# Will this change to a Trainium2 kernel pass its check?

The kernel runs 3 model parts in a row (bertb, ebf, cerebras) on the 8 cores of one Trainium2 chip. It is written with Tile and Bass and kept as a source tree under src/, which a build step joins into one file. The check builds it, runs it in the instruction-level simulator with the race detector on, and compares the outputs with a reference. The source before the change passes.

## The change

~~~diff
--- a/src/bertb/ffn.py
+++ b/src/bertb/ffn.py
@@ -1,7 +1,7 @@
 from src.bertb.config import LOC, WIDE
 from src.bertb.plan import B_DOWN, B_O
 from src.common import stream
-from src.common.mm import accumulate, pair
+from src.common.mm import accumulate, pair, warm
 from src.common.types import ACT
 from src.common.vec import column
 COLS = (slice(0, 64), slice(64, WIDE))
@@ -29,6 +29,7 @@
             accumulate(nc, ps, [(t["ones"][:, 0:m], t["rows0"][:, B_O + 384 * b : B_O + 384 * b + 384])], start=False, stop=False)
     for w in wo:
         stream.arrived(nc.tensor, s, w)
+    warm(k, 1, 12)
     nc.tensor.wait_ge(s.rx["mix0a"], 16)
     nc.tensor.wait_ge(s.rx["mix0b"], 16)
     nc.tensor.wait_ge(s.pool, n.pool)
--- a/src/bertb/norms.py
+++ b/src/bertb/norms.py
@@ -1,6 +1,6 @@
 from src.bertb.config import EPS
 from src.common import norm, transpose
-from src.common.mm import cols, halves, pair
+from src.common.mm import cols, halves, pair, warm
 from src.common.types import ALU
 from src.common.vec import column
 def stats0(k, n, ps, shift):
@@ -28,6 +28,7 @@
     stats0(k, n._replace(dve=n.dve + 4, pool=n.pool + 2), x0, True)
     nc.scalar.wait_ge(s.dve, n.dve + 8)
     norm.normalize(nc, s, t["zhat0"][:], x0, t["stat"], 128, 0)
+    warm(k, 1, 5)
     nc.tensor.wait_ge(s.dve, n.dve + 4)
     transpose.to_psum(nc, s, k.arena, t["zhat1"], t["ident"], 120, (4, 5))
     outs = [t["x1T"][:, c, 64:184] for c in range(6)]
@@ -35,6 +36,7 @@
     transpose.out_dve(nc, s, k.arena, outs, gain, bias, 120, 4)
     nc.scalar.wait_ge(s.pe, n.pe + 2)
     transpose.out_act(nc, s, k.arena, outs, gain, bias, 120, 5)
+    warm(k, 1, 7)
     nc.tensor.wait_ge(s.act, n.act + 1)
     for c in range(3):
         op = nc.tensor.transpose(k.arena.bank16(6 + c // 2, 128, 128, 128 * (c % 2)), t["zhat0"][:, 128 * c : 128 * c + 128], t["ident"][:])
--- a/src/cerebras/mlp.py
+++ b/src/cerebras/mlp.py
@@ -1,7 +1,7 @@
 from src.cerebras.config import COLS, EPS, T
 from src.cerebras.plan import B_DOWN
 from src.common import exchange, norm, stream
-from src.common.mm import accumulate, cols
+from src.common.mm import accumulate, cols, warm
 from src.common.types import ACT, ALU, F32
 from src.common.vec import column
 BANKS = (0, 5, 6, 7)
@@ -19,6 +19,7 @@
         nc.vector.wait_ge(s.pool, n.pool + 2 * i + 2)
         rows = t["xhat4"][:, i, :].rearrange("p (r c) -> p r c", r=8)
         nc.vector.tensor_scalar(rows, t["row_all"][:, :, i, 0:COLS], col(norm.MEAN), col(norm.RSTD), ALU.subtract, ALU.mult).then_inc(s.dve, 1)
+        warm(k, 1, (14, 6)[i])
         nc.tensor.wait_ge(s.dve, dve + 2)
         src = lambda c: k.arena.bank16(BANKS[2 * i + (c >= ON_DVE)], 128, 128, 128 * (c - ON_DVE if c >= ON_DVE else c))
         for c in range(12):
@@ -76,6 +77,7 @@
     nc.tensor.wait_ge(s.act, n.act)
     bias = (t["ones"][:, 0:128], t["rows2"][:, B_DOWN : B_DOWN + COLS])
     accumulate(nc, ps, [(t["ident"][:], t["row_own"][:, i, 0:COLS]), bias], stop=False)
+    warm(k, 2, (8, 4)[i])
     nc.tensor.wait_ge(s.rx["sum2" + "ab"[i]], 16)
     accumulate(nc, ps, [(t["ident"][:], t["sum_all"][:, r, i, :]) for r in range(8)], start=False).then_inc(s.pe, 1)
     nc.vector.wait_ge(s.pe, n.pe + 1)
--- a/src/cerebras/out.py
+++ b/src/cerebras/out.py
@@ -1,7 +1,7 @@
 from src.cerebras.config import COLS, head_a
 from src.cerebras.plan import B_O
 from src.common import exchange, stream
-from src.common.mm import accumulate
+from src.common.mm import accumulate, warm
 from src.common.types import F32
 def emit(k, n):
     nc, s, t = k.nc, k.s, k.t
@@ -11,6 +11,7 @@
     for i in range(2):
         accumulate(nc, bank(i), [(t["ident"][:], t["xs2"][:, i, :]), (t["ones"][:, 0:128], t["rows2"][:, B_O : B_O + COLS])], stop=False)
     stream.arrived(nc.tensor, s, w)
+    warm(k, 7, 8)
     for i in range(2):
         nc.tensor.wait_ge(s.rx["mix2a" if i == 0 else "mix2b"], 16)
         heads = [(t["mix_all"][:, 2 * j + i, 128:256], w.tensor[:, 3 * j + 1, :]) for j in range(4)]
--- a/src/cerebras/project.py
+++ b/src/cerebras/project.py
@@ -1,7 +1,7 @@
 from src.cerebras.config import SCALE, T
 from src.cerebras.plan import B_V
 from src.common import stream
-from src.common.mm import accumulate, cols
+from src.common.mm import accumulate, cols, warm
 from src.common.types import ACT, ALU
 from src.common.vec import column
 def gains(k, n):
@@ -25,6 +25,7 @@
         accumulate(nc, k.arena.bank(bank + a, 128, T), [(w.tensor[:, c, 128 * a : 128 * a + 128], t["hT"][:, c, :]) for c in range(12)]).then_inc(s.pe, 1)
 def emit(k, n):
     nc, s, t = k.nc, k.s, k.t
+    warm(k, 7, 14)
     nc.tensor.wait_ge(s.dve, n.dve)
     nc.tensor.wait_ge(s.act, n.act)
     bk, bq = cols(t["vec"], column("cerebras_b_k"), 2), cols(t["vec"], column("cerebras_b_q"), 2)
--- a/src/common/mm.py
+++ b/src/common/mm.py
@@ -4,6 +4,9 @@
         if after and i == 0:
             op.wait_op(after[0], after[1], "sem-ge")
     return op
+def warm(k, bank, n):
+    for _ in range(n):
+        k.nc.tensor.matmul(k.arena.bank(bank, 128, 512), k.t["ident"][:], k.t["ones"][:], start=True, stop=True)
 def pair(arena, bank, m):
     return arena.bank(bank, m, 1024).rearrange("p (b x) -> p b x", b=2)[:, :, 0:384]
 def halves(ap):
--- a/src/ebf/attend.py
+++ b/src/ebf/attend.py
@@ -65,10 +65,8 @@
     accumulate(nc, ps, [(t["probT"][:, h % 2, g, :], t["value_all"][:, g, HEAD * h : HEAD * h + HEAD]) for g in range(6)]).then_inc(att["av"], 1)
 def emit(k, n):
     nc, s, att, t = k.nc, k.s, k.s.att, k.t
-    nc.tensor.wait_ge(s.act, n.act)
-    nc.vector.memset(t["prob"][96:128], 0.0).then_inc(s.dve, 1)
-    nc.scalar.wait_ge(s.dve, n.dve + 1)
-    nc.tensor.wait_ge(s.dve, n.dve + 1)
+    nc.tensor.wait_ge(s.act, n.act - 5)
+    nc.scalar.wait_ge(s.pool, n.pool - 2)
     score(k, n, 0)
     score(k, n, 1)
     exponential(k, n, 0)
@@ -77,29 +75,32 @@
             exponential(k, n, h + 1)
         if h + 2 < HEADS:
             score(k, n, h + 2)
-        if h == 1:
-            conv.taps(k, n.pe, n.dve + 1, 0, 7)
+        if h == 0:
+            nc.tensor.wait_ge(s.dve, n.dve - 9)
+        elif h == 1:
+            nc.tensor.wait_ge(s.act, n.act)
+            conv.taps(k, n.pe, n.dve, 0, 7)
         elif h == 3:
-            conv.taps(k, n.pe + 2, n.dve + 2, 1, 7)
+            conv.taps(k, n.pe + 2, n.dve + 1, 1, 7)
         elif h == 5:
-            conv.taps(k, n.pe + 3, n.dve + 3, 2, 7)
+            conv.taps(k, n.pe + 3, n.dve + 2, 2, 7)
         elif h == 7:
-            conv.project(k, n.pe + 4, n.dve + 4, 0, 7)
+            conv.project(k, n.pe + 4, n.dve + 3, 0, 7)
         turn(k, n, h)
         copy(k, n, h)
         if h == 8:
-            nc.tensor.wait_ge(s.dve, n.dve + 7)
+            nc.tensor.wait_ge(s.dve, n.dve + 6)
         if h:
             product(k, n, h - 1)
     product(k, n, HEADS - 1)
     sums = t["max_sum"][:, 12:24]
     nc.vector.wait_ge(att["ex"], ATT["ex"] + HEADS)
     nc.vector.reciprocal(sums, sums).then_inc(s.dve, 1)
-    nc.vector.wait_ge(s.dve, n.dve + 8)
+    nc.vector.wait_ge(s.dve, n.dve + 7)
     nc.vector.wait_ge(att["av"], ATT["av"] + HEADS)
     mix = k.arena.bank(6, LOC, 768).rearrange("p (h e) -> p h e", h=HEADS)
     each = sums.unsqueeze(2).broadcast_to([LOC, HEADS, HEAD])
     nc.vector.tensor_tensor(t["mixn"][0:LOC, :].rearrange("p (h e) -> p h e", h=HEADS), mix, each, ALU.mult).then_inc(s.dve, 1)
-    conv.project(k, n.pe + 6, n.dve + 9, 1, 5)
-    return n._replace(pe=n.pe + 7, dve=n.dve + 12)
+    conv.project(k, n.pe + 6, n.dve + 8, 1, 5)
+    return n._replace(pe=n.pe + 7, dve=n.dve + 11)
 
--- a/src/ebf/gate.py
+++ b/src/ebf/gate.py
@@ -18,7 +18,7 @@
         if h % 6 == 0:
             stream.arrived(nc.tensor, s, w)
         if i < 4:
-            nc.tensor.wait_ge(s.dve, n.dve)
+            nc.tensor.wait_ge(s.dve, n.dve - 6)
             nc.tensor.wait_ge(s.act, n.act)
         ps, free = k.arena.bank(i % 4, 128, LOC), (s.act, n.act + i - 3) if i >= 4 else None
         weights = lambda c: w.tensor[:, c, 128 * (h % 6) : 128 * (h % 6) + 128]
@@ -29,6 +29,7 @@
     return n._replace(pe=n.pe + 26, act=n.act + 24, dve=n.dve + 5, pool=n.pool + 1)
 def sum_channels(k, n):
     k.nc.tensor.wait_ge(k.s.act, n.act + 12)
+    k.nc.tensor.wait_ge(k.s.dve, n.dve)
     ones = k.t["ones"][:, 0:128]
     accumulate(k.nc, k.arena.bank(4, 128, LOC), [(ones, k.t["uT"][:, c, :]) for c in range(12)]).then_inc(k.s.pe, 1)
 def everywhere(stat):
--- a/src/ebf/hand.py
+++ b/src/ebf/hand.py
@@ -1,5 +1,5 @@
 from src.common import exchange, norm
-from src.common.mm import halves
+from src.common.mm import halves, warm
 from src.ebf.config import EPS
 def emit(k, n):
     nc, s, t = k.nc, k.s, k.t
@@ -12,6 +12,7 @@
     nc.vector.wait_ge(s.act, n.act)
     norm.stats(nc, s, n.dve, n.pool, halves(x), t["stat"], m, 0, EPS, t["par"], shift=False)
     norm.apply(nc, s, n.dve + 3, n.pool + 2, t["xhat3"][:], x, t["stat"], m, 0)
+    warm(k, 1, 8)
     nc.tensor.wait_ge(s.dve, n.dve + 4)
     for c in range(6):
         op = nc.tensor.transpose(k.arena.bank16(0, 128, m, m * c), t["xhat3"][:, 128 * c : 128 * c + 128], t["ident"][0:m, 0:m])
--- a/src/ebf/mlp.py
+++ b/src/ebf/mlp.py
@@ -1,5 +1,5 @@
 from src.common import norm, stream, transpose
-from src.common.mm import accumulate, cols, halves, pair
+from src.common.mm import accumulate, cols, halves, pair, warm
 from src.common.types import ACT
 from src.common.vec import column
 from src.ebf.config import D, EPS, OWN
@@ -12,6 +12,7 @@
     norm.apply(nc, s, n.dve + 3, n.pool + 2, halves(t["xhat2"][:]), x, t["stat"], OWN, 0)
     nc.scalar.wait_ge(s.dve, n.dve + 4)
     nc.scalar.copy(halves(t["x2"][:]), x).then_inc(s.act, 1)
+    warm(k, 2, 8)
     nc.tensor.wait_ge(s.dve, n.dve + 4)
     transpose.to_psum(nc, s, k.arena, t["xhat2"], t["ident"], OWN, (0, 1))
     outs = [t["h2T"][:, c, :] for c in range(6)]
--- a/src/ebf/norm_in.py
+++ b/src/ebf/norm_in.py
@@ -1,5 +1,5 @@
 from src.common import norm, transpose
-from src.common.mm import cols, halves
+from src.common.mm import cols, halves, warm
 from src.common.vec import column
 from src.ebf.config import EPS, LOC
 def emit(k, n):
@@ -8,6 +8,7 @@
     nc.vector.wait_ge(s.dve, n.dve)
     norm.stats(nc, s, n.dve, n.pool, halves(x), t["stat"], LOC, 16, EPS, t["par"], shift=False)
     norm.apply(nc, s, n.dve + 3, n.pool + 2, t["xhat"][:], x, t["stat"], LOC, 16)
+    warm(k, 5, 16)
     nc.tensor.wait_ge(s.dve, n.dve + 4)
     transpose.to_psum(nc, s, k.arena, t["xhat"], t["ident"], LOC, (0, 1))
     nc.vector.wait_ge(s.pe, n.pe + 1)
--- a/src/ebf/plan.py
+++ b/src/ebf/plan.py
@@ -28,8 +28,8 @@
             ("rows1", [128, 2304], BF16, 0),
             ("mixn", [128, D], BF16, 4608),
             ("mixT1", [128, 6, LOC], BF16, 6144),
-            ("aT", [128, 12, LOC], BF16, 9632),
-            ("uT", [128, 12, LOC], BF16, 12512),
+            ("aT", [128, 12, LOC], BF16, 9600),
+            ("uT", [128, 12, LOC], BF16, 12480),
             ("cT", [128, 12, LOC], BF16, 15392),
             ("sq", [128, 12, LOC], BF16, 18272),
             ("mean_g", [128, LOC], F32, 21152),
--- a/src/ebf/taps.py
+++ b/src/ebf/taps.py
@@ -22,10 +22,12 @@
     k.nc.gpsimd.tensor_copy(k.t["sel"][:, 0:OWN].rearrange("p (g q) -> p g q", g=3), own(k.t["ident"][0:LOC, 0:LOC])).then_inc(k.s.pool, 1)
     return n._replace(pool=n.pool + 5)
 def late_pads(k, n):
+    k.nc.gpsimd.memset(k.t["prob"][96:128], 0.0).then_inc(k.s.pool, 1)
     k.nc.gpsimd.wait_ge(k.s.dve, n.dve)
+    k.nc.gpsimd.wait_ge(k.s.pool, n.pool + 1)
     for name in ("mT", "hid1T"):
         k.nc.gpsimd.memset(k.t[name][:, :, OWN:], 0.0).then_inc(k.s.pool, 1)
-    return n._replace(pool=n.pool + 2)
+    return n._replace(pool=n.pool + 3)
 def diagonals(k, out, first, taps):
     t, shape = k.t, [128, taps, 128]
     for c in range(12):
~~~

## Review

The diff moves aT from 9632 to 9600 and uT from 12512 to 12480 in src/ebf/plan.py, adds warm matmuls on several banks, and moves the prob memset to gpsimd. This look asks which tiles src/ebf/plan.py places next to aT and uT and where prob, mT and hid1T lie.

~~~text
$ cat -n src/ebf/plan.py | sed -n '1,75p'
1	from concourse import bass
2	from src.bertb import plan as before
3	from src.common import arena as A
4	from src.common.stream import Unit, by_chunks
5	from src.common.types import BF16, F32
6	from src.ebf.config import D, LOC, MID, OWN
7	PE_NORM = before.PE_END
8	PE_KEYS = PE_NORM + 2
9	PE_VALUES = PE_KEYS + 6
10	PE_GATE = PE_VALUES + 2
11	PE_QUERIES = PE_GATE + 26
12	PE_SCALE = PE_QUERIES + 6
13	PE_ATTEND = PE_SCALE + 1
14	PE_PROJECT = PE_ATTEND + 7
15	PE_MERGE = PE_PROJECT + 8
16	PE_NORM_M = PE_MERGE + 4
17	PE_UP = PE_NORM_M + 2
18	PE_DOWN = PE_UP + 12
19	PE_HAND = PE_DOWN + 1
20	PE_END = PE_HAND + 1
21	B_V, B_MERGE, B_DOWN = 0, 768, 1536
22	PB = 1552
23	def tensors(arena):
24	    diagonals = A.table(arena, A.DIAG, A.WORK, [("dg7", [128, 12, 7, 128], BF16, 0), ("dg3", [128, 12, 3, 128], BF16, 21504)])
25	    return diagonals | A.table(
26	        arena, A.WORK, A.END,
27	        [
28	            ("rows1", [128, 2304], BF16, 0),
29	            ("mixn", [128, D], BF16, 4608),
30	            ("mixT1", [128, 6, LOC], BF16, 6144),
31	            ("aT", [128, 12, LOC], BF16, 9632),
32	            ("uT", [128, 12, LOC], BF16, 12512),
33	            ("cT", [128, 12, LOC], BF16, 15392),
34	            ("sq", [128, 12, LOC], BF16, 18272),
35	            ("mean_g", [128, LOC], F32, 21152),
36	            ("var_g", [LOC, 2], F32, 21632),
37	            ("diag_g", [LOC, LOC], F32, 27840),
38	            ("gated", [128, 12, MID], BF16, 22112),
39	            ("pairT", [128, 12, MID], BF16, 24576),
40	            ("mT", [128, 12, 128], BF16, 15392),
41	            ("ones_f", [128, 128], F32, 27328),
42	            ("prob", [128, 2, D], BF16, 29344),
43	            ("probT", [128, 2, 6, 128], BF16, 32416),
44	            ("key_all", [128, 8, 6, OWN], BF16, 35648),
45	            ("value_all", [128, 6, D], BF16, 44864),
46	            ("xhat", [LOC, D], BF16, 54080),
47	            ("haT", [128, 6, LOC], BF16, 55616),
48	            ("hgT", [128, 6, LOC], BF16, 57056),
49	            ("key_own", [128, 6, OWN], BF16, 58496),
50	            ("value_own", [OWN, D], BF16, 59648),
51	            ("qT", [128, 6, 128], BF16, 61184),
52	            ("x2", [OWN, D], BF16, 65792),
53	            ("xhat2", [OWN, D], BF16, 67328),
54	            ("h2T", [128, 6, OWN], BF16, 68864),
55	            ("hid1T", [128, 12, 128], BF16, 18464),
56	            ("y1", [OWN, D], BF16, 61184),
57	            ("hand_all", [128, 8, 6, 32], BF16, 62720),
58	            ("max_sum", [LOC, 24], F32, 28320),
59	            ("sel", [LOC, 128], BF16, 27040),
60	            ("ha_own", [128, 6, 128], BF16, 68672),
61	            ("xhat3", [32, D], BF16, 54080),
62	            ("hand_own", [128, 6, 32], BF16, 58496),
63	        ],
64	    )
65	def units(ins, pbpad, pid):
66	    w = lambda name, c0, c1: ins[f"ebf_w_{name}"][:, c0:c1].rearrange("(k p) n -> p k n", p=128)
67	    rows = lambda name, r0, r1: ins[f"ebf_w_{name}"][r0:r1, :].rearrange("(k p) n -> p k n", p=128)
68	    out = [
69	        Unit("ebf_k", [128, 6, D], by_chunks(w("k", 0, D), 3), PE_VALUES),
70	        Unit("ebf_v", [128, 6, D], by_chunks(w("v", 0, D), 3), PE_GATE),
71	    ]
72	    for b, done in ((2, 6), (3, 12), (0, 19), (1, 26)):
73	        out.append(Unit(f"ebf_in{b}", [128, 6, D], by_chunks(w("in", D * b, D * b + D), 3), PE_GATE + done))
74	    out.append(Unit("ebf_q", [128, 6, D], by_chunks(w("q", 0, D), 3), PE_SCALE))
75	    for b in range(2):
~~~

Lines 25-33 of src/ebf/plan.py place mixT1 at 6144, aT at 9600 after the change, uT at 12480 and cT at 15392; line 2 imports src.bertb plan as the earlier phase. This look follows that import: which tiles does src/bertb/plan.py place in the bytes near 9600 to 9632, and in the ranges of prob and probT?

~~~text
$ cat -n src/bertb/plan.py | sed -n '1,75p'
1	from concourse import bass
2	from src.bertb.config import D, HALF, LOC, T, WIDE
3	from src.common import arena as A
4	from src.common.stream import Unit, by_chunks
5	from src.common.types import BF16, F32
6	PAD = T + 8
7	def tensors(arena):
8	    first = [
9	        ("xs", [128, 10, D], BF16, 0),
10	        ("xT", [128, 6, PAD], BF16, 15360),
11	        ("wkqv", [128, 3, 6, 192], BF16, 30816),
12	        ("ka", [128, T], BF16, 42336),
13	        ("kb", [128, T], BF16, 44896),
14	        ("qa", [128, T], BF16, 47456),
15	        ("qbn", [64, PAD], BF16, 50016),
16	        ("qb", [128, 8 * HALF], BF16, 52608),
17	        ("vab", [128, 10, 2, 128], BF16, 54080),
18	        ("recv", [128, 8, WIDE], BF16, 59200),
19	        ("rows0", [128, 2112], BF16, 62272),
20	        ("own", [120, 2, D], BF16, 67136),
21	        ("gm_bm", [120, 2, D], BF16, 70208),
22	        ("pm", [128, 8], F32, 73280),
23	        ("nm", [128, 16], BF16, 73312),
24	        ("y0a", [128, 384], BF16, 73568),
25	        ("y0b", [120, D], BF16, 75104),
26	    ]
27	    over_xs = [
28	        ("pt", [128, 4, 512], BF16, 0),
29	        ("mixa", [64, PAD], BF16, 4096),
30	        ("send", [128, 8, LOC], BF16, 6688),
31	        ("rinv", [64, 512], F32, 9632),
32	        ("kept", [64, 2, 480], F32, 11680),
33	    ]
34	    ffn = [
35	        ("zhat0", [128, 384], BF16, 15360),
36	        ("zhat1", [120, D], BF16, 16896),
37	        ("x1T", [128, 6, WIDE], BF16, 18432),
38	        ("hidT", [128, 24, WIDE], BF16, 20736),
39	        ("tmp0", [128, 384], F32, 15360),
40	        ("gm_bm0", [128, 2, 384], BF16, 33024),
41	        ("tmp1", [120, D], F32, 29952),
42	    ]
43	    return A.table(arena, A.WORK, A.END, first + over_xs + ffn)
44	PE_PROJECT, PE_VEC, PE_ATTEND, PE_OUT, PE_NORM, PE_UP, PE_DOWN, PE_END = 0, 16, 19, 22, 24, 28, 52, 57
45	ATT = {"sc": 32, "mx": 32, "nm": 16, "rw": 16, "rc": 5, "st": 50, "ex": 50, "av": 50, "mv": 5}
46	B_KQV, B_O, B_DOWN = 0, 576, 1344
47	def units(ins):
48	    wo, up, down = ins["bertb_w_o"], ins["bertb_w_up"], ins["bertb_w_down"]
49	    lo, hi = slice(0, 64), slice(64, 128)
50	    out = []
51	    for h in range(2):
52	        a = bass.AP(wo, 128 * h * D, [[D, 64], [192 * D, 4], [1, D]])
53	        b = bass.AP(wo, 64 * D, [[D, 64], [192 * D, 4], [1, D]])
54	        out.append(Unit(f"bertb_wo{h}", [128, 4, D], [(lo, a), (hi, b)], PE_NORM))
55	    for b in range(4):
56	        src = up[:, 768 * b : 768 * b + 768].rearrange("(k p) n -> p k n", p=128)
57	        out.append(Unit(f"bertb_up{b}", [128, 6, 768], by_chunks(src, 3), PE_UP + 6 * b + 6))
58	    for b in range(4):
59	        src = down[768 * b : 768 * b + 768, :].rearrange("(k p) n -> p k n", p=128)
60	        out.append(Unit(f"bertb_down{b}", [128, 6, D], by_chunks(src, 3), PE_DOWN + b + 1 + b // 3))
61	    return out
~~~

Lines 28-41 of src/bertb/plan.py put send at 6688 with rinv following at 9632, and hidT at 20736 and tmp1 at 29952 near prob (29344 to 32416). Whether send reaches past 9600 hangs on LOC. This look asks for the sizes LOC, WIDE and OWN and for the lines that use send, prob, tmp1 and late_pads.

~~~text
$ grep -rnE '^(LOC|WIDE|OWN|T|HALF|MID|D)\b.*=|^[A-Z, ]+ = |"send"\]|"prob"\]|"tmp1"\]|late_pads|"aT"\]|\.warm|sum_channels' src
src/ebf/config.py:1:D = 768
src/ebf/config.py:2:HEADS = 12
src/ebf/config.py:3:HEAD = 64
src/ebf/config.py:4:WIN = 40
src/ebf/config.py:5:LOC = 3 * WIN
src/ebf/config.py:6:NEAR = 34
src/ebf/config.py:7:MID = 3 * NEAR
src/ebf/config.py:8:OWN = 96
src/ebf/config.py:9:CH = 1536
src/ebf/config.py:10:TAPS = 7
src/ebf/config.py:11:EPS = 1e-5
src/ebf/output.py:2:SENDS = 3
src/ebf/gate.py:6:ORDER = tuple(range(12, 24)) + tuple(range(12))
src/ebf/gate.py:13:            sum_channels(k, n)
src/ebf/gate.py:27:        dst = t["uT"][:, h - 12, :] if h >= 12 else t["aT"][:, h, :]
src/ebf/gate.py:30:def sum_channels(k, n):
src/ebf/plan.py:22:PB = 1552
src/ebf/conv.py:15:    a = t["aT"][:, chunks, :].rearrange("p c (g q) -> p c g q", g=3)[:, :, :, 3:37]
src/ebf/taps.py:24:def late_pads(k, n):
src/ebf/attend.py:35:        out=t["prob"][0:LOC, h % 2, :], in_=k.arena.bank(2 * (h % 2), LOC, 768), func=ACT.Exp, bias=t["max_sum"][:, h : h + 1],
src/ebf/attend.py:45:        op = nc.tensor.transpose(k.arena.bank16(4 + h % 2, 128, 128, 128 * g), t["prob"][:, h % 2, 128 * g : 128 * g + 128], t["ident"][:])
src/ebf/attend.py:69:    nc.vector.memset(t["prob"][96:128], 0.0).then_inc(s.dve, 1)
src/schedule.py:83:    n = taps.late_pads(k, n)
src/common/norm.py:2:MEAN, VAR, RSTD, SHIFT = 12, 13, 14, 15
src/common/norm.py:3:REGION = 16
src/common/arena.py:2:BASE = 16512
src/common/arena.py:3:SLOT = 9216
src/common/arena.py:5:CONST = BASE + N_SLOT * SLOT
src/common/arena.py:7:DIAG = CONST + CONST_BYTES
src/common/arena.py:9:WORK = DIAG + DIAG_BYTES
src/common/arena.py:10:END = 229344
src/common/arena.py:11:BANK = 512
src/common/exchange.py:3:ARRIVED = 16
src/common/sems.py:15:ATT = ("sc", "mx", "nm", "rw", "rc", "st", "ex", "av", "mv")
src/common/sems.py:16:RX = ("mix0a", "mix0b", "key0", "key1", "val0", "val1", "hand", "seg2", "mix2a", "mix2b", "row2a", "row2b", "sum2a", "sum2b", "out0", "out1", "out2a", "out2b")
src/common/sems.py:17:FIRST = ("pid", "wk", "wq", "wv", "x0", "x1", "x2", "x3", "x4", "vec", "row", "rows0", "xpad", "own", "bcast", "bcast0", "pbpad", "row1", "row2", "vec2", "xs2", "ebf_bias0", "ebf_bias1")
src/common/types.py:7:ALU = mybir.AluOpType
src/common/types.py:8:ACT = mybir.ActivationFunctionType
src/common/types.py:9:AX = mybir.AxisListType
src/common/vec.py:2:COLUMNS = [
(85 lines in all)
~~~

The grep gave ebf LOC as 3 * 40 and OWN as 96, showed late_pads called at line 83 of src/schedule.py, and cut off its list, so send, tmp1 and bertb LOC were not shown. This look follows that call: what order of phases leads to late_pads, gate and attend?

~~~text
$ cat -n src/schedule.py | sed -n '38,117p'
38	        store(tc, outs, dram, t)
39	def bertb(k, pid):
40	    nc, s, t = k.nc, k.s, k.t
41	    n = Counts()
42	    consts.load_id(nc, s, t)
43	    load.first_act(k)
44	    load.first_sync(k)
45	    n = consts.emit(nc, s, n, t)
46	    load.first_pool(k)
47	    load.rows_sync(k)
48	    load.own_sync(k, pid)
49	    vec.load(nc, s, k.ins, t["vec_rows"])
50	    cer_load.columns(k, pid)
51	    ebf_load.position_bias(k)
52	    stream.load(nc, s, [u for u in k.u.values() if u.after <= bertb_plan.PE_OUT])
53	    n = project.frames(k, n)
54	    n = project.emit(k, n)
55	    n = project.half_of_b(k, n)
56	    n = vec.transpose(nc, s, n, k.arena, t["vec_rows"], t["ident"], t["vec"], 0)
57	    n = taps.gate(k, n)
58	    n = attend.emit(k, n)
59	    n = attend.send_a(k, n)
60	    attend.send_b(k)
61	    n = ffn.pads(k, n)
62	    load.late_sync(k)
63	    ebf_load.rows(k, n.pool)
64	    n = taps.merge(k, n)
65	    n = ffn.project(k, n)
66	    stream.load(nc, s, [u for u in k.u.values() if bertb_plan.PE_OUT < u.after <= ebf_plan.PE_ATTEND])
67	    n = norms.norm_a(k, n)
68	    before_up = n
69	    ffn.up(k, n)
70	    n = ffn.down(k, before_up)
71	    n = norms.norm_m1(k, n, bertb_plan.PE_END - 1)
72	    return taps.select(k, n)
73	def ebf(k, n, pid):
74	    n = norm_in.emit(k, n)
75	    n = ebf_project.keys(k, n)
76	    n = ebf_project.values(k, n)
77	    ebf_project.send(k, n)
78	    n = norms.norm_m0(k, n, bertb_plan.PE_END)
79	    output.send(k, n)
80	    n = gate.up(k, n)
81	    n = ebf_project.queries(k, n)
82	    n = gate.scale(k, n)
83	    n = taps.late_pads(k, n)
84	    n = ebf_attend.emit(k, n)
85	    n = cer_load.zero(k, n)
86	    cer_load.rows(k, n, pid)
87	    stream.load(k.nc, k.s, [u for u in k.u.values() if u.after > ebf_plan.PE_ATTEND])
88	    n = merge.project(k, n)
89	    n = merge.emit(k, n)
90	    n = mlp.norm_m(k, n)
91	    before_up = n
92	    mlp.up(k, n)
93	    n = mlp.down(k, before_up)
94	    n = hand.emit(k, n)
95	    ebf_output.send(k, n)
96	    exchange.collect(k, "out0", output.SENDS)
97	    return n
98	def cerebras(k, n, pid):
99	    n = cer_load.masks(k, n)
100	    cer_load.residual(k, pid)
101	    n = cer_project.gains(k, n)
102	    n = cer_project.emit(k, n)
103	    n = cer_attend.emit(k, n)
104	    n = cer_out.emit(k, n)
105	    n = cer_mlp.norm_m(k, n)
106	    exchange.collect(k, "out1", ebf_output.SENDS)
107	    n = cer_mlp.up(k, n)
108	    n = cer_mlp.down(k, n)
109	    for i in range(2):
110	        n = cer_mlp.total(k, n, i)
111	        cer_output.send(k, n, i)
112	    for i in range(2):
113	        exchange.collect(k, "out2" + "ab"[i], 1)
114	    exchange.leave(k, 14, output.SENDS + ebf_output.SENDS + 2)
115	def store(tc, outs, dram, t):
116	    nc = tc.nc
117	    with tc.If(nc.partition_id() == 0):
~~~

src/schedule.py lines 58-60 run attend.emit, send_a and send_b ahead of ffn.pads; lines 74-84 run gate.up, queries, scale, late_pads and ebf_attend in that order, with no byte layout shown. This look follows send_a and the tile send of src/bertb/plan.py: who writes it, what reads it, and what waits for that read?

~~~text
$ cat -n src/bertb/attend.py | sed -n '118,185p'
118	    nc.tensor.wait_ge(s.act, n.act)
119	    nc.tensor.wait_ge(s.dve, n.dve)
120	    nc.tensor.wait_ge(s.pool, 12)
121	    nc.scalar.preload_act_table_set("natural_log_exp_and_others")
122	    nc.scalar.wait_ge(s.pe, n.pe)
123	    nc.vector.wait_ge(s.pe, n.pe)
124	    nc.vector.memset(k.t["mixa"][:, T:], 0.0)
125	    for c in range(3):
126	        for half in HALVES[2 * c : 2 * c + 2]:
127	            run(k, (score, *half))
128	        project.values(k, n, c)
129	    turn(k, 0, 0)
130	    turn(k, 0, 1)
131	    row_copy(k, 0)
132	    for half in HALVES[6:EARLY]:
133	        run(k, (score, *half))
134	    nc.tensor.wait_ge(s.act, n.act + 3)
135	    n = n._replace(pe=n.pe + 3, act=n.act + 3)
136	    for c in range(len(CHUNKS)):
137	        turned(k, c, 0)
138	        turned(k, c, 1)
139	        for i in range(N_KEY):
140	            exponential(k, c, i)
141	            if i == 1 and c:
142	                inverse(k, n, c - 1)
143	                mix(k, n, c - 1)
144	            for item in ahead(c, i):
145	                run(k, item)
146	            product(k, c, i)
147	            if i + 2 < N_KEY:
148	                turned(k, c, i + 2)
149	        if c + 1 < len(CHUNKS):
150	            row_copy(k, c + 1)
151	    inverse(k, n, c)
152	    mix(k, n, c)
153	    return n._replace(act=n.act + 2 * len(CHUNKS), dve=n.dve + 4)
154	def send_a(k, n):
155	    nc, s, t = k.nc, k.s, k.t
156	    nc.gpsimd.wait_ge(s.att["mv"], 3)
157	    nc.gpsimd.wait_ge(s.pool, n.pool)
158	    send = t["send"][0:64]
159	    nc.gpsimd.tensor_copy(send[:, :, 0:64], t["mixa"][:, 0:SEG0].rearrange("p (r q) -> p r q", r=8)).then_inc(s.pool, 1)
160	    segs = windows(t["mixa"], SEG0 - 4, 40).rearrange("p (g r) q -> p g r q", g=3)
161	    nc.gpsimd.tensor_copy(send[:, :, 64:].rearrange("p r (g q) -> p g r q", g=3), segs).then_inc(s.pool, 1)
162	    nc.gpsimd.wait_ge(s.pool, n.pool + 2)
163	    scatter(k, slice(0, 64), "mix0a")
164	    return n._replace(pool=n.pool + 2)
165	def send_b(k):
166	    k.nc.gpsimd.wait_ge(k.s.att["mv"], len(CHUNKS))
167	    scatter(k, slice(64, 128), "mix0b")
168	def scatter(k, rows, sem):
169	    t = k.t
170	    exchange.scatter(k, t["recv"][rows, :, 0:LOC], t["send"][rows].rearrange("p r q -> p (r q)"), sem, "R p (S f) -> S p R f")
~~~

Lines 159-170 of src/bertb/attend.py fill send rows 0:64 to its end on gpsimd and hand all of send to exchange.scatter; no wait for the end of that read is printed. LOC is still unread. This look follows exchange.scatter: how does src/common/exchange.py read the source, and which semaphore tells the sender that the read is over?

~~~text
$ cat -n src/common/exchange.py | sed -n '1,60p'
1	from concourse import replica_groups as groups
2	N_CORE = 8
3	ARRIVED = 16
4	def scatter(k, out, in_, sem, pattern):
5	    k.nc.gpsimd.remote_dma_broadcast_einops(out, in_, remote_sem=k.s.rx[sem], local_sem=k.s.tx, rearrange=pattern)
6	def gather(k, out, in_, sem, pattern, **sizes):
7	    k.nc.gpsimd.remote_dma_broadcast_einops(out, in_, remote_sem=k.s.rx[sem], local_sem=k.s.tx, repeat=pattern, sizes=sizes or None)
8	def arms(k):
9	    for arm in k.nc.gpsimd.switch_core_id(n=128):
10	        rank = arm.logical % N_CORE
11	        phys = groups.logical_to_physical_core_id(arm.logical - rank)
12	        to = type(arm.pa).from_phys(phys)
13	        mask = groups.get_dma_mask_from_physical(arm.pa.phys, phys)
14	        def send(out, in_, sem):
15	            k.nc.gpsimd.remote_dma(
16	                out_ap=out, in_ap=in_, remote_sem=k.s.rx[sem], local_sem=k.s.sent, pid=to.pnc, routing_id=to.rid, dma_engine_mask=mask
17	            )
18	        yield rank, send
19	def collect(k, sem, count):
20	    for arm in k.nc.gpsimd.switch_core_id(n=128):
21	        if arm.logical % N_CORE == 0:
22	            k.nc.gpsimd.wait_ge(k.s.rx[sem], count * sum(engines(r) for r in range(N_CORE)))
23	    k.nc.gpsimd.nop().then_inc(k.s.done, 1)
24	def leave(k, broadcasts, sends):
25	    for arm in k.nc.gpsimd.switch_core_id(n=128):
26	        k.nc.gpsimd.wait_ge(k.s.sent, engines(arm.logical % N_CORE) * sends)
27	    k.nc.gpsimd.wait_ge(k.s.tx, ARRIVED * broadcasts)
28	def engines(rank):
29	    return 16 if rank < 4 else 8
~~~

The printed lines 159-170 of src/bertb/attend.py leave the writer of the reused bytes open: src/ebf/gate.py was in the diff and the grep showed aT picked as a destination at its line 27. This look asks what engine writes aT, in which order after uT, and which waits stand ahead of that write.

~~~text
$ cat -n src/ebf/gate.py | sed -n '1,65p'
1	from src.common import stream
2	from src.common.mm import accumulate, cols
3	from src.common.types import ACT, ALU
4	from src.common.vec import column
5	from src.ebf.config import CH, EPS, LOC
6	ORDER = tuple(range(12, 24)) + tuple(range(12))
7	SUM_AT, VAR_AT = 13, 20
8	def up(k, n):
9	    nc, s, t = k.nc, k.s, k.t
10	    bias = cols(t["vec"], column("ebf_b_in"), 24)
11	    for i, h in enumerate(ORDER):
12	        if i == SUM_AT:
13	            sum_channels(k, n)
14	            center(k, n)
15	        if i == VAR_AT:
16	            variance(k, n)
17	        w = k.u[f"ebf_in{h // 6}"]
18	        if h % 6 == 0:
19	            stream.arrived(nc.tensor, s, w)
20	        if i < 4:
21	            nc.tensor.wait_ge(s.dve, n.dve)
22	            nc.tensor.wait_ge(s.act, n.act)
23	        ps, free = k.arena.bank(i % 4, 128, LOC), (s.act, n.act + i - 3) if i >= 4 else None
24	        weights = lambda c: w.tensor[:, c, 128 * (h % 6) : 128 * (h % 6) + 128]
25	        accumulate(nc, ps, [(weights(c), t["hgT"][:, c, :]) for c in range(6)], after=free).then_inc(s.pe, 1)
26	        nc.scalar.wait_ge(s.pe, n.pe + i + 1 + (i >= SUM_AT) + (i >= VAR_AT))
27	        dst = t["uT"][:, h - 12, :] if h >= 12 else t["aT"][:, h, :]
28	        nc.scalar.activation(out=dst, in_=ps, func=ACT.Gelu_apprx_tanh, bias=bias[h]).then_inc(s.act, 1)
29	    return n._replace(pe=n.pe + 26, act=n.act + 24, dve=n.dve + 5, pool=n.pool + 1)
30	def sum_channels(k, n):
31	    k.nc.tensor.wait_ge(k.s.act, n.act + 12)
32	    ones = k.t["ones"][:, 0:128]
33	    accumulate(k.nc, k.arena.bank(4, 128, LOC), [(ones, k.t["uT"][:, c, :]) for c in range(12)]).then_inc(k.s.pe, 1)
34	def everywhere(stat):
35	    return stat.unsqueeze(1).broadcast_to([128, 12, LOC])
36	def center(k, n):
37	    nc, s, t = k.nc, k.s, k.t
38	    nc.vector.wait_ge(s.pe, n.pe + SUM_AT + 1)
39	    nc.vector.tensor_scalar(t["mean_g"][:], k.arena.bank(4, 128, LOC), 1.0 / CH, None, ALU.mult).then_inc(s.dve, 1)
40	    nc.vector.wait_ge(s.dve, n.dve + 1)
41	    nc.vector.tensor_tensor(t["cT"][:], t["uT"][:], everywhere(t["mean_g"][:]), ALU.subtract).then_inc(s.dve, 1)
42	    nc.vector.wait_ge(s.dve, n.dve + 2)
43	    nc.vector.tensor_tensor(t["sq"][:], t["cT"][:], t["cT"][:], ALU.mult).then_inc(s.dve, 1)
44	def variance(k, n):
45	    nc, s, t = k.nc, k.s, k.t
46	    nc.tensor.wait_ge(s.dve, n.dve + 3)
47	    var = k.arena.bank(5, LOC, 1)
48	    accumulate(nc, var, [(t["sq"][:, c, :], t["ones"][:, 0:1]) for c in range(12)]).then_inc(s.pe, 1)
49	    nc.vector.wait_ge(s.pe, n.pe + VAR_AT + 2)
50	    nc.vector.tensor_scalar(t["var_g"][:, 0:1], var, 1.0 / CH, EPS, ALU.mult, ALU.add).then_inc(s.dve, 1)
51	    nc.gpsimd.wait_ge(s.dve, n.dve + 4)
52	    nc.gpsimd.tensor_tensor(t["var_g"][:, 1:2], t["var_g"][:, 0:1], t["par"][0:LOC, 4:5], ALU.pow).then_inc(s.pool, 1)
53	    nc.vector.wait_ge(s.pool, n.pool + 1)
54	    nc.vector.tensor_scalar(t["diag_g"][:], t["ident"][0:LOC, 0:LOC], t["var_g"][:, 1:2], None, ALU.mult).then_inc(s.dve, 1)
55	def scale(k, n):
56	    nc, s, t = k.nc, k.s, k.t
57	    nc.tensor.wait_ge(s.dve, n.dve)
58	    accumulate(nc, k.arena.bank(4, 128, LOC), [(t["ones_f"][0:LOC, :], t["diag_g"][:])]).then_inc(s.pe, 1)
59	    nc.vector.wait_ge(s.pe, n.pe + 1)
60	    nc.vector.tensor_tensor(t["cT"][:], t["cT"][:], everywhere(k.arena.bank(4, 128, LOC)), ALU.mult).then_inc(s.dve, 1)
61	    gain, bias = cols(t["vec"], column("ebf_g_s"), 12), cols(t["vec"], column("ebf_b_s"), 12)
62	    nc.vector.wait_ge(s.dve, n.dve + 1)
63	    nc.scalar.wait_ge(s.dve, n.dve + 1)
64	    for c in range(7):
65	        nc.vector.tensor_scalar(t["uT"][:, c, :], t["cT"][:, c, :], gain[c], bias[c], ALU.mult, ALU.add).then_inc(s.dve, 1)
~~~

Line 5 of src/common/exchange.py has the scatter count its local end on s.tx, waited for at line 27 in leave; line 28 of src/ebf/gate.py has ACT write aT from step 12, with no printed wait on s.tx. This look follows s.tx and LOC: which other lines wait on s.tx or on rx, and what is bertb LOC?

~~~text
$ grep -rnE '\btx\b|wait_ge\(.*rx\[|^[A-Z0-9_, ]*(LOC|WIDE|SEG0)[A-Z0-9_, ]* = |exchange\.(scatter|gather)\(|after=.*rx\[|def norm_m0' src
src/ebf/config.py:5:LOC = 3 * WIN
src/ebf/hand.py:7:    nc.gpsimd.wait_ge(s.tx, 96)
src/ebf/hand.py:10:    exchange.gather(k, k.dram["y1_all"][:, :], x, "seg2", "R p f -> S (R p) f")
src/ebf/hand.py:22:    exchange.gather(k, t["hand_all"][:].rearrange("p r c q -> p r (c q)"), t["hand_own"][:].rearrange("p c q -> p (c q)"), "hand", "R p f -> S p R f")
src/ebf/project.py:46:    nc.gpsimd.wait_ge(s.tx, 32)
src/ebf/project.py:52:        exchange.gather(k, to, mine, f"key{i}", "R p f -> S p R f")
src/ebf/project.py:57:        exchange.gather(k, t["value_all"][:, :, part], t["value_own"][:, part], f"val{i}", "R (g i) f -> S (R i) g f", g=6)
src/ebf/attend.py:22:        nc.tensor.wait_ge(s.rx[f"key{h // 6}"], 16)
src/ebf/attend.py:61:        nc.tensor.wait_ge(s.rx[f"val{h // 6}"], 16)
src/common/exchange.py:5:    k.nc.gpsimd.remote_dma_broadcast_einops(out, in_, remote_sem=k.s.rx[sem], local_sem=k.s.tx, rearrange=pattern)
src/common/exchange.py:7:    k.nc.gpsimd.remote_dma_broadcast_einops(out, in_, remote_sem=k.s.rx[sem], local_sem=k.s.tx, repeat=pattern, sizes=sizes or None)
src/common/exchange.py:22:            k.nc.gpsimd.wait_ge(k.s.rx[sem], count * sum(engines(r) for r in range(N_CORE)))
src/common/exchange.py:27:    k.nc.gpsimd.wait_ge(k.s.tx, ARRIVED * broadcasts)
src/common/sems.py:12:    tx: object
src/common/sems.py:29:        tx=new("tx"),
src/cerebras/mlp.py:16:        nc.vector.wait_ge(s.rx["row2" + "ab"[i]], 16)
src/cerebras/mlp.py:70:        exchange.scatter(k, t["sum_all"][:, :, i, :], t["part"][:, i, :], "sum2" + "ab"[i], "R p (S c) -> S p R c")
src/cerebras/mlp.py:79:    nc.tensor.wait_ge(s.rx["sum2" + "ab"[i]], 16)
src/cerebras/project.py:10:    nc.vector.wait_ge(s.rx["hand"], 16)
src/cerebras/project.py:11:    nc.scalar.wait_ge(s.rx["hand"], 16)
src/cerebras/attend.py:38:        exchange.gather(k, t["mix_all"][:, :, part], t["mix_own"][:, part], sem, "R p f -> S p R f")
src/cerebras/load.py:37:    k.nc.sync.wait_ge(k.s.rx["seg2"], 16)
src/cerebras/out.py:15:        nc.tensor.wait_ge(s.rx["mix2a" if i == 0 else "mix2b"], 16)
src/cerebras/out.py:24:        exchange.gather(k, t["row_all"][:, :, i, :].bitcast(F32), t["row_own"][:, i, :].bitcast(F32), "row2" + "ab"[i], "R p f -> S p R f")
src/bertb/config.py:10:SEG0 = 512
src/bertb/config.py:11:LOC = 64 + SEGS * WIN
src/bertb/config.py:13:WIDE = 64 + 128
src/bertb/ffn.py:32:    nc.tensor.wait_ge(s.rx["mix0a"], 16)
src/bertb/ffn.py:33:    nc.tensor.wait_ge(s.rx["mix0b"], 16)
src/bertb/attend.py:170:    exchange.scatter(k, t["recv"][rows, :, 0:LOC], t["send"][rows].rearrange("p r q -> p (r q)"), sem, "R p (S f) -> S p R f")
src/bertb/norms.py:63:def norm_m0(k, n, pe):
~~~

src/ebf/project.py line 46 has gpsimd wait for s.tx 32, and the grep shows LOC as 64 + SEGS * WIN, values unprinted. Whether that wait reaches ACT before aT is written is open, since gate now waits for n.dve - 6. This look follows norm_m0, two calls before gate.up: what order do its gpsimd, DVE and ACT steps carry?

~~~text
$ cat -n src/bertb/norms.py | sed -n '1,80p'
1	from src.bertb.config import EPS
2	from src.common import norm, transpose
3	from src.common.mm import cols, halves, pair
4	from src.common.types import ALU
5	from src.common.vec import column
6	def stats0(k, n, ps, shift):
7	    nc, s, stat = k.nc, k.s, k.t["stat"]
8	    nc.vector.bn_stats(out=stat[:, 0:6], in_=ps).then_inc(s.dve, 1)
9	    nc.vector.wait_ge(s.dve, n.dve + 1)
10	    nc.vector.tensor_copy(stat[0:64, 6:12], stat[64:128, 0:6]).then_inc(s.dve, 1)
11	    nc.vector.wait_ge(s.dve, n.dve + 2)
12	    two = stat[0:64, 0:12].rearrange("p (a b) -> p a b", a=2)
13	    nc.vector.bn_aggr(out=stat[0:64, norm.MEAN : norm.VAR + 1], in_=two).then_inc(s.dve, 1)
14	    norm.rstd(nc, s, n.dve + 3, n.pool, stat, 64, 0, EPS, k.t["par"])
15	    if shift:
16	        norm.shift_op(nc, s, n.pool + 2, stat, 64, 0)
17	    nc.vector.wait_ge(s.pool, n.pool + 2 + shift)
18	    last = norm.SHIFT if shift else norm.RSTD
19	    nc.vector.tensor_copy(stat[64:128, norm.MEAN : last + 1], stat[0:64, norm.MEAN : last + 1]).then_inc(s.dve, 1)
20	def norm_a(k, n):
21	    nc, s, t = k.nc, k.s, k.t
22	    gain, bias = cols(t["vec"], column("bertb_g_a"), 6), cols(t["vec"], column("bertb_b_a"), 6)
23	    x1, x0 = pair(k.arena, 2, 120), k.arena.bank(0, 128, 384)
24	    nc.vector.wait_ge(s.pe, n.pe - 1)
25	    norm.stats(nc, s, n.dve, n.pool, x1, t["stat"], 120, 16, EPS, t["par"], shift=False)
26	    norm.apply(nc, s, n.dve + 3, n.pool + 2, halves(t["zhat1"][:]), x1, t["stat"], 120, 16)
27	    nc.vector.wait_ge(s.pe, n.pe)
28	    stats0(k, n._replace(dve=n.dve + 4, pool=n.pool + 2), x0, True)
29	    nc.scalar.wait_ge(s.dve, n.dve + 8)
30	    norm.normalize(nc, s, t["zhat0"][:], x0, t["stat"], 128, 0)
31	    nc.tensor.wait_ge(s.dve, n.dve + 4)
32	    transpose.to_psum(nc, s, k.arena, t["zhat1"], t["ident"], 120, (4, 5))
33	    outs = [t["x1T"][:, c, 64:184] for c in range(6)]
34	    nc.vector.wait_ge(s.pe, n.pe + 1)
35	    transpose.out_dve(nc, s, k.arena, outs, gain, bias, 120, 4)
36	    nc.scalar.wait_ge(s.pe, n.pe + 2)
37	    transpose.out_act(nc, s, k.arena, outs, gain, bias, 120, 5)
38	    nc.tensor.wait_ge(s.act, n.act + 1)
39	    for c in range(3):
40	        op = nc.tensor.transpose(k.arena.bank16(6 + c // 2, 128, 128, 128 * (c % 2)), t["zhat0"][:, 128 * c : 128 * c + 128], t["ident"][:])
41	        if c:
42	            op.then_inc(s.pe, 1)
43	    for b in range(2):
44	        nc.vector.wait_ge(s.pe, n.pe + 3 + b)
45	        for c in ((0, 1), (2,))[b]:
46	            for half in range(2):
47	                src = k.arena.bank16(6 + b, 128, 64, 128 * (c % 2) + 64 * half)
48	                chunk = c + 3 * half
49	                nc.vector.tensor_scalar(t["x1T"][:, chunk, 0:64], src, gain[chunk], bias[chunk], ALU.mult, ALU.add).then_inc(s.dve, 1)
50	    return n._replace(dve=n.dve + 17, pool=n.pool + 5, act=n.act + 4, pe=n.pe + 4)
51	def norm_m1(k, n, pe):
52	    nc, s, t = k.nc, k.s, k.t
53	    ps = pair(k.arena, 6, 120)
54	    nc.vector.wait_ge(s.first["bcast"], 32)
55	    nc.vector.wait_ge(s.pe, pe)
56	    norm.stats(nc, s, n.dve, n.pool, ps, t["stat"], 120, 16, EPS, t["par"], shift=False)
57	    nc.vector.wait_ge(s.dve, n.dve + 3)
58	    scale(k, n._replace(dve=n.dve + 3, pool=n.pool + 2), halves(t["tmp1"][:]), ps, halves(t["gm_bm"][:, 0, :]), t["stat"][0:120, 16:32])
59	    nc.vector.scalar_tensor_tensor(
60	        t["y0b"][:], t["tmp1"][:], t["stat"][0:120, 16 + norm.RSTD : 17 + norm.RSTD], t["gm_bm"][:, 1, :], ALU.mult, ALU.add
61	    ).then_inc(s.dve, 1)
62	    return n._replace(dve=n.dve + 5, pool=n.pool + 2)
63	def norm_m0(k, n, pe):
64	    nc, s, t = k.nc, k.s, k.t
65	    ps = k.arena.bank(4, 128, 384)
66	    nc.vector.wait_ge(s.first["bcast0"], 64)
67	    nc.vector.wait_ge(s.pe, pe)
68	    stats0(k, n, ps, False)
69	    nc.vector.wait_ge(s.dve, n.dve + 4)
70	    scale(k, n._replace(dve=n.dve + 4, pool=n.pool + 2), t["tmp0"][:], ps, t["gm_bm0"][:, 0, :], t["stat"][:, 0:16])
71	    rstd = t["stat"][:, norm.RSTD : norm.RSTD + 1]
72	    nc.vector.scalar_tensor_tensor(t["y0a"][:], t["tmp0"][:], rstd, t["gm_bm0"][:, 1, :], ALU.mult, ALU.add).then_inc(s.dve, 1)
73	    return n._replace(dve=n.dve + 6, pool=n.pool + 2)
74	def scale(k, n, tmp, ps, gain, stat):
75	    nc, s = k.nc, k.s
76	    nc.vector.scalar_tensor_tensor(tmp, ps, stat[:, norm.MEAN : norm.MEAN + 1], gain, ALU.subtract, ALU.mult).then_inc(s.dve, 1)
77	    nc.vector.wait_ge(s.dve, n.dve + 1)
78	    nc.vector.wait_ge(s.pool, n.pool)
~~~

norm_m0 (lines 63-73) adds six DVE counts, reads bank 4 and puts no step on ACT, so n.dve - 6 drops all six of its DVE steps, among them those that follow its gpsimd steps. Windows of 40 with g=3 (bertb/attend.py 160-161) make LOC 184. This look follows line 46 of src/ebf/project.py: does anything after the s.tx wait reach PE or ACT before aT is written?

~~~text
$ cat -n src/ebf/project.py | sed -n '1,80p'
1	from src.common import exchange, stream
2	from src.common.mm import accumulate, cols, pair
3	from src.common.types import ACT, ALU
4	from src.common.vec import column
5	from src.ebf.config import D, LOC, OWN, own
6	from src.ebf.plan import B_V
7	def keys(k, n):
8	    nc, s, t = k.nc, k.s, k.t
9	    w = k.u["ebf_k"]
10	    stream.arrived(nc.tensor, s, w)
11	    nc.tensor.wait_ge(s.dve, n.dve - 3)
12	    nc.tensor.wait_ge(s.act, n.act - 3)
13	    bias = cols(t["vec"], column("ebf_b_k"), 6)
14	    for m in range(6):
15	        free = (s.act if m % 2 else s.dve, (n.act if m % 2 else n.dve) + m // 2) if m >= 2 else None
16	        ps = k.arena.bank(2 + m % 2, 128, LOC)
17	        accumulate(nc, ps, [(w.tensor[:, c, 128 * m : 128 * m + 128], t["haT"][:, c, :]) for c in range(6)], after=free).then_inc(s.pe, 1)
18	        dst = t["key_own"][:, m, :].rearrange("p (g q) -> p g q", g=3)
19	        if m % 2:
20	            nc.scalar.wait_ge(s.pe, n.pe + m + 1)
21	            nc.scalar.activation(out=dst, in_=own(ps), func=ACT.Identity, bias=bias[m]).then_inc(s.act, 1)
22	        else:
23	            nc.vector.wait_ge(s.pe, n.pe + m + 1)
24	            nc.vector.tensor_scalar(dst, own(ps), bias[m], None, ALU.add).then_inc(s.dve, 1)
25	    return n._replace(pe=n.pe + 6, dve=n.dve + 3, act=n.act + 3)
26	def values(k, n):
27	    nc, s, t = k.nc, k.s, k.t
28	    w = k.u["ebf_v"]
29	    stream.arrived(nc.tensor, s, w)
30	    nc.tensor.wait_ge(s.first["row1"], 48)
31	    nc.vector.tensor_copy(t["ha_own"][:, :, 0:OWN].rearrange("p c (g q) -> p c g q", g=3), t["haT"][:].rearrange("p c (g q) -> p c g q", g=3)[:, :, :, 4:36]).then_inc(s.dve, 1)
32	    nc.tensor.wait_ge(s.dve, n.dve + 1)
33	    nc.tensor.wait_ge(s.pool, n.pool)
34	    for b in range(2):
35	        ps = pair(k.arena, 6, 128)[:, b]
36	        part = slice(384 * b, 384 * b + 384)
37	        accumulate(nc, ps, [(t["ones"][:, 0:128], t["rows1"][:, B_V + 384 * b : B_V + 384 * b + 384])], stop=False)
38	        accumulate(nc, ps, [(t["ha_own"][:, c, :], w.tensor[:, c, part]) for c in range(6)], start=False).then_inc(s.pe, 1)
39	    nc.vector.wait_ge(s.pe, n.pe + 1)
40	    nc.vector.tensor_copy(t["value_own"][:, 0:384], pair(k.arena, 6, OWN)[:, 0]).then_inc(s.dve, 1)
41	    nc.scalar.wait_ge(s.pe, n.pe + 2)
42	    nc.scalar.copy(t["value_own"][:, 384:], pair(k.arena, 6, OWN)[:, 1]).then_inc(s.act, 1)
43	    return n._replace(pe=n.pe + 2, dve=n.dve + 2, act=n.act + 1)
44	def send(k, n):
45	    nc, s, t = k.nc, k.s, k.t
46	    nc.gpsimd.wait_ge(s.tx, 32)
47	    for i in range(2):
48	        nc.gpsimd.wait_ge(s.dve, n.dve - 3 + i)
49	        nc.gpsimd.wait_ge(s.act, n.act - 3 + 2 * i)
50	        part = slice(3 * i, 3 * i + 3)
51	        to, mine = t["key_all"][:, :, part].rearrange("p r m q -> p r (m q)"), t["key_own"][:, part].rearrange("p m q -> p (m q)")
52	        exchange.gather(k, to, mine, f"key{i}", "R p f -> S p R f")
53	    nc.gpsimd.wait_ge(s.dve, n.dve)
54	    nc.gpsimd.wait_ge(s.act, n.act)
55	    for i in range(2):
56	        part = slice(384 * i, 384 * i + 384)
57	        exchange.gather(k, t["value_all"][:, :, part], t["value_own"][:, part], f"val{i}", "R (g i) f -> S (R i) g f", g=6)
58	def queries(k, n):
59	    nc, s, t = k.nc, k.s, k.t
60	    w = k.u["ebf_q"]
61	    stream.arrived(nc.tensor, s, w)
62	    bias = cols(t["vec"], column("ebf_b_q"), 6)
63	    for m in range(6):
64	        ps, free = k.arena.bank(6 + m % 2, 128, LOC), (s.act, n.act + m - 1) if m >= 2 else None
65	        accumulate(nc, ps, [(w.tensor[:, c, 128 * m : 128 * m + 128], t["haT"][:, c, :]) for c in range(6)], after=free).then_inc(s.pe, 1)
66	        nc.scalar.wait_ge(s.pe, n.pe + m + 1)
67	        nc.scalar.activation(out=t["qT"][:, m, 0:LOC], in_=ps, func=ACT.Identity, bias=bias[m], scale=0.125).then_inc(s.act, 1)
68	    return n._replace(pe=n.pe + 6, act=n.act + 6)
~~~

src/ebf/project.py lines 46-57 follow the s.tx wait with gpsimd sends; of their semaphores, rx key and val are awaited by PE at src/ebf/attend.py 22 and 61, which run after gate; values (26-43) ends earlier. What remains is whether rx mix0a and mix0b, awaited by PE in ffn.py 32-33, already order the local read of send. This look asks where the library defines the broadcast's completion and its two semaphores.

~~~text
$ grep -rnE 'remote_dma_broadcast|local_sem.*(source|read|sent|complete|done|finish)|remote_sem.*(arriv|written|complete|done)' lib/concourse
(library or docs, not printed)
~~~

The grep points to lib/concourse/bass.py line 811 for the broadcast's definition. This look asks whether line 811 onward makes the local or the remote semaphore the sign that the source has been read.

~~~text
$ cat -n lib/concourse/bass.py | sed -n '805,872p'
(library or docs, not printed)
~~~

Lines 811-846 of lib/concourse/bass.py pass the two semaphores on separately and do not say which ends the source read, so that stays open. The weighing is of send against aT, with the attend, bank and prob hazards set beside it: does the check report a data race on the 32 bytes at 9600?

## Verdict

1. The change moves aT from 9632 to 9600 and uT from 12512 to 12480, and lowers gate's PE wait to n.dve - 6.
2. norm_m0 adds six DVE counts (norms.py 63-73), so hgT's earlier DVE writers stay covered. Its bank 4 is not one of gate's banks 0-3; the added wait guards bank 4 in sum_channels. tmp0 is 15360 to 16896; uT now ends at 12480 + 12*120*2 = 15360, so those two no longer overlap.
3. send starts at 6688 and spans 8*184*2 = 2944 bytes, to 9632. aT chunk 0 now covers send's last 32 bytes, columns of slot 7.
4. The scatter reads send and counts s.tx; gpsimd waits for 32 at ebf/project.py 46. Before, that reached ACT through norm_m0's gpsimd power, DVE and gate's n.dve wait.
5. Now ACT writes aT chunk 0 at step 12, while the restored n.dve wait is in sum_channels at step 13. The printed PE and ACT waits before step 12 carry nothing after the s.tx wait. PE's mix0 waits tell of arrivals here; likely they do not end this core's read for slot 7.
6. prob: gpsimd passed variance's DVE wait (gate.py 51) before late_pads, which likely orders tmp1 and hidT.
7. Open: scale's tail, attend's n.dve - 9 and n.act - 5, the warm banks, the library's completion rule. Step 5 weighs most: a data race.

Forecast: data race.

## The check

~~~text
tile_stack_bertb_ebf_cerebras.py: 42 modules, 1976 lines
E   concourse.bass_interp.WorkerRaceCondition: Worker process crashed during simulation: 1 (exit code 1), 2 (exit code 1), 3 (exit code 1), 4 (exit code 1), 5 (exit code 1), 6 (exit code 1), 7 (exit code 1), 8 (exit code 1)
E   Worker 1 raised bass_rust.RaceCondition: Single-core race (core 0)
E   WRITE(timed_kernel/aT_138) without proper synchronization with prior op READ(timed_kernel/send_123) that updates tx to 16, but this WRITE only waited on tx >= 0. The prior op reads the source of core 0's remote-DMA group 0: 7 of 8 directions arrived; core 0 semaphore 145: arrival value 2, this WRITE is ordered after 16; core 1 semaphore 145: arrival value 4, this WRITE is ordered after 0; core 7 semaphore 145: arrival value 6, this WRITE is ordered after 0; core 4 semaphore 145: arrival value 6, this WRITE is ordered after 0; core 2 semaphore 145: arrival value 6, this WRITE is ordered after 0; core 6 semaphore 145: arrival value 6, this WRITE is ordered after 0; core 3 semaphore 145: arrival value 6, this WRITE is ordered after 0 (semaphore values counted in increments since the start of the program).
E   Prior Instruction I-1167 :  PL RemoteDMABroadcastHostgenTriggerAnt out=[dt.bfloat16@timed_kernel/recv_113_set:[[1536, 64], [192, 8], [1, 184]]] in=[dt.bfloat16@timed_kernel/send_123_set:[[1472, 64], [1, 1472]]] contiguous_bytes=368 remote_sem=145 remote_sem_name=rx_mix0a local_sem_update=SyncUpdate(sync_type='semaphore', id=163, ant_name='tx', update_mode='sem-add-imm', update_value=16, update_reg=None) src_stride_d=368 src_stride_i=262144 src_stride_j=0 dst_stride_s=384 dst_stride_i=262144 dst_stride_j=0 dim_i=64 dim_j=1 dst_shared=False cce=0 cce_dtype=0 replica_group_size=8 port_peer_only=False  layer=timed_kernel
E   Current Instruction I-2790 : ACT Activation wait:S[pe]>=80 out=[dt.bfloat16@timed_kernel/aT_138_set:[[1440, 128], [1, 120]]] in=[dt.float32@psum_set:[[4096, 128], [1, 120]], dt.float32@timed_kernel/vec_97_set+60:[[384, 128], [1, 1]], 1, 0] func=ActivationFunctionType.Gelu_apprx_tanh  update:S[act]++1 layer=timed_kernel
E   Prior READ AP: PhysicalAccessPattern(ap=[[1472, 64], [1, 184]], offset=1288, dtype=dt.bfloat16, dynamic_ap_info=None, memref='timed_kernel/send_123', memsetref='timed_kernel/send_123_set', shape_register=None, bass_ap=None)
E   Current WRITE AP: PhysicalAccessPattern(ap=[[1440, 128], [1, 120]], offset=0, dtype=dt.bfloat16, dynamic_ap_info=None, memref='timed_kernel/aT_138', memsetref='timed_kernel/aT_138_set', shape_register=None, bass_ap=None)
E   Shadow view of prior READ:536
E   Shadow view of current WRITE:1303
E   Prior Instruction Traceback:
E     File "test_sim_stack_bertb_ebf_cerebras.py", line 1161, in test_tile_stack_bertb_ebf_cerebras
E       _rtest()
E     File "test_sim_stack_bertb_ebf_cerebras.py", line 867, in test_tile_stack_bertb_ebf_cerebras
E       _ret = tile_stack_bertb_ebf_cerebras_kernel(tc, ins, outs)
E     File "src/main.py:15, in tile_stack_bertb_ebf_cerebras_kernel
E       schedule__run(tc, ins, outs)
E     File "src/schedule.py:35, in schedule__run
E       n = schedule__bertb(k, pid)
E     File "src/schedule.py:59, in schedule__bertb
E       n = bertb_attend__send_a(k, n)
E     File "src/bertb/attend.py:163, in bertb_attend__send_a
E       bertb_attend__scatter(k, slice(0, 64), "mix0a")
E     File "src/bertb/attend.py:170, in bertb_attend__scatter
E       common_exchange__scatter(k, t["recv"][rows, :, 0:bertb_config__LOC], t["send"][rows].rearrange("p r q -> p (r q)"), sem, "R p (S f) -> S p R f")
E     File "src/common/exchange.py:5, in common_exchange__scatter
E       k.nc.gpsimd.remote_dma_broadcast_einops(out, in_, remote_sem=k.s.rx[sem], local_sem=k.s.tx, rearrange=pattern)
E     File "concourse/bass.py", line 830, in remote_dma_broadcast_einops
E   Current Instruction Traceback:
E     File "test_sim_stack_bertb_ebf_cerebras.py", line 1161, in test_tile_stack_bertb_ebf_cerebras
E       _rtest()
E     File "test_sim_stack_bertb_ebf_cerebras.py", line 867, in test_tile_stack_bertb_ebf_cerebras
E       _ret = tile_stack_bertb_ebf_cerebras_kernel(tc, ins, outs)
E     File "src/main.py:15, in tile_stack_bertb_ebf_cerebras_kernel
E       schedule__run(tc, ins, outs)
E     File "src/schedule.py:36, in schedule__run
E       n = schedule__ebf(k, n, pid)
E     File "src/schedule.py:80, in schedule__ebf
E       n = ebf_gate__up(k, n)
E     File "src/ebf/gate.py:28, in ebf_gate__up
E       nc.scalar.activation(out=dst, in_=ps, func=common_types__ACT.Gelu_apprx_tanh, bias=bias[h]).then_inc(s.act, 1)
E   caused by RuntimeError: in instruction I-2790: OpDebugInfo(OpDebugInfoData { op_name: None, tensorizer_id: None, filename: Some("tile_stack_bertb_ebf_cerebras.py"), lineno: Some(1483), bass_funcname: Some("ebf_gate__up"), kernel_name: Some("test_tile_stack_bertb_ebf_cerebras:timed_kernel"), 
E   (The other workers' errors are in this exception's `raised`, and on stderr.)
1 failed
~~~

## Finding the cause

The output names a READ of send (mix0a scatter, slot 7, element offset 1288) against the aT write of src/ebf/gate.py line 28, ordered only after s.tx 0. The stretch 9632 to 15360 holds 5728 bytes, and aT with uT need 5760. This look asks how scale ends, and so which counts the lowered attend waits reach.

~~~text
$ cat -n src/ebf/gate.py | sed -n '8,75p'
8	def up(k, n):
9	    nc, s, t = k.nc, k.s, k.t
10	    bias = cols(t["vec"], column("ebf_b_in"), 24)
11	    for i, h in enumerate(ORDER):
12	        if i == SUM_AT:
13	            sum_channels(k, n)
14	            center(k, n)
15	        if i == VAR_AT:
16	            variance(k, n)
17	        w = k.u[f"ebf_in{h // 6}"]
18	        if h % 6 == 0:
19	            stream.arrived(nc.tensor, s, w)
20	        if i < 4:
21	            nc.tensor.wait_ge(s.dve, n.dve - 6)
22	            nc.tensor.wait_ge(s.act, n.act)
23	        ps, free = k.arena.bank(i % 4, 128, LOC), (s.act, n.act + i - 3) if i >= 4 else None
24	        weights = lambda c: w.tensor[:, c, 128 * (h % 6) : 128 * (h % 6) + 128]
25	        accumulate(nc, ps, [(weights(c), t["hgT"][:, c, :]) for c in range(6)], after=free).then_inc(s.pe, 1)
26	        nc.scalar.wait_ge(s.pe, n.pe + i + 1 + (i >= SUM_AT) + (i >= VAR_AT))
27	        dst = t["uT"][:, h - 12, :] if h >= 12 else t["aT"][:, h, :]
28	        nc.scalar.activation(out=dst, in_=ps, func=ACT.Gelu_apprx_tanh, bias=bias[h]).then_inc(s.act, 1)
29	    return n._replace(pe=n.pe + 26, act=n.act + 24, dve=n.dve + 5, pool=n.pool + 1)
30	def sum_channels(k, n):
31	    k.nc.tensor.wait_ge(k.s.act, n.act + 12)
32	    k.nc.tensor.wait_ge(k.s.dve, n.dve)
33	    ones = k.t["ones"][:, 0:128]
34	    accumulate(k.nc, k.arena.bank(4, 128, LOC), [(ones, k.t["uT"][:, c, :]) for c in range(12)]).then_inc(k.s.pe, 1)
35	def everywhere(stat):
36	    return stat.unsqueeze(1).broadcast_to([128, 12, LOC])
37	def center(k, n):
38	    nc, s, t = k.nc, k.s, k.t
39	    nc.vector.wait_ge(s.pe, n.pe + SUM_AT + 1)
40	    nc.vector.tensor_scalar(t["mean_g"][:], k.arena.bank(4, 128, LOC), 1.0 / CH, None, ALU.mult).then_inc(s.dve, 1)
41	    nc.vector.wait_ge(s.dve, n.dve + 1)
42	    nc.vector.tensor_tensor(t["cT"][:], t["uT"][:], everywhere(t["mean_g"][:]), ALU.subtract).then_inc(s.dve, 1)
43	    nc.vector.wait_ge(s.dve, n.dve + 2)
44	    nc.vector.tensor_tensor(t["sq"][:], t["cT"][:], t["cT"][:], ALU.mult).then_inc(s.dve, 1)
45	def variance(k, n):
46	    nc, s, t = k.nc, k.s, k.t
47	    nc.tensor.wait_ge(s.dve, n.dve + 3)
48	    var = k.arena.bank(5, LOC, 1)
49	    accumulate(nc, var, [(t["sq"][:, c, :], t["ones"][:, 0:1]) for c in range(12)]).then_inc(s.pe, 1)
50	    nc.vector.wait_ge(s.pe, n.pe + VAR_AT + 2)
51	    nc.vector.tensor_scalar(t["var_g"][:, 0:1], var, 1.0 / CH, EPS, ALU.mult, ALU.add).then_inc(s.dve, 1)
52	    nc.gpsimd.wait_ge(s.dve, n.dve + 4)
53	    nc.gpsimd.tensor_tensor(t["var_g"][:, 1:2], t["var_g"][:, 0:1], t["par"][0:LOC, 4:5], ALU.pow).then_inc(s.pool, 1)
54	    nc.vector.wait_ge(s.pool, n.pool + 1)
55	    nc.vector.tensor_scalar(t["diag_g"][:], t["ident"][0:LOC, 0:LOC], t["var_g"][:, 1:2], None, ALU.mult).then_inc(s.dve, 1)
56	def scale(k, n):
57	    nc, s, t = k.nc, k.s, k.t
58	    nc.tensor.wait_ge(s.dve, n.dve)
59	    accumulate(nc, k.arena.bank(4, 128, LOC), [(t["ones_f"][0:LOC, :], t["diag_g"][:])]).then_inc(s.pe, 1)
60	    nc.vector.wait_ge(s.pe, n.pe + 1)
61	    nc.vector.tensor_tensor(t["cT"][:], t["cT"][:], everywhere(k.arena.bank(4, 128, LOC)), ALU.mult).then_inc(s.dve, 1)
62	    gain, bias = cols(t["vec"], column("ebf_g_s"), 12), cols(t["vec"], column("ebf_b_s"), 12)
63	    nc.vector.wait_ge(s.dve, n.dve + 1)
64	    nc.scalar.wait_ge(s.dve, n.dve + 1)
65	    for c in range(7):
66	        nc.vector.tensor_scalar(t["uT"][:, c, :], t["cT"][:, c, :], gain[c], bias[c], ALU.mult, ALU.add).then_inc(s.dve, 1)
67	    for c in range(7, 12):
68	        nc.scalar.activation(out=t["uT"][:, c, :], in_=t["cT"][:, c, :], func=ACT.Identity, bias=bias[c], scale=gain[c]).then_inc(s.act, 1)
69	    nc.vector.wait_ge(s.dve, n.dve + 8)
70	    nc.vector.wait_ge(s.act, n.act + 5)
71	    for side, edge in ((2, slice(0, 4)), (3, slice(LOC - 4, LOC))):
72	        nc.vector.tensor_scalar(t["uT"][:, :, edge], t["uT"][:, :, edge], t["par"][:, side : side + 1], None, ALU.mult).then_inc(s.dve, 1)
73	    return n._replace(pe=n.pe + 1, dve=n.dve + 10, act=n.act + 5)
~~~

scale adds ten DVE counts and five ACT counts (gate.py line 73), so attend's n.dve - 9 falls just after the bank 4 multiply at line 61 and n.act - 5 just before scale's ACT steps. The edge multiplies at 71-72 still end at n.dve. This look asks which waits precede conv.taps reading uT in src/ebf/attend.py.

~~~text
$ cat -n src/ebf/attend.py | sed -n '8,87p'
8	    return tensor[64 * (head % 2) : 64 * (head % 2) + 64]
9	def score(k, n, h):
10	    nc, s, att, t = k.nc, k.s, k.s.att, k.t
11	    bias = k.u[f"ebf_bias{h // 6}"]
12	    if h % 6 == 0:
13	        stream.arrived(nc.tensor, s, bias)
14	    free = (att["ex"], ATT["ex"] + h - 1) if h >= 2 else None
15	    ps = k.arena.bank(2 * (h % 2), 128, 768)
16	    for g in range(3):
17	        window = bias.tensor[:, h % 6, 256 * g : 256 * g + 256].rearrange("p (r a i) -> p a r i", r=8, a=2)
18	        op = accumulate(nc, ps[:, 256 * g : 256 * g + 256], [(t["flip"][0:LOC, :], window)], start=g != 1, stop=False, after=None if g else free)
19	    if h % 6 == 5:
20	        op.then_inc(s.pe, 1)
21	    if h in (0, 6):
22	        nc.tensor.wait_ge(s.rx[f"key{h // 6}"], 16)
23	    for g in range(3):
24	        keys = rows_of(t["key_all"], h)[:, :, h // 2, 32 * g : 32 * g + 32].rearrange("p r (a i) -> p a r i", a=2)
25	        op = accumulate(nc, ps[:, 256 * g : 256 * g + 256], [(rows_of(t["qT"], h)[:, h // 2, :], keys)], start=False, stop=g != 0)
26	    op.then_inc(att["sc"], 1)
27	    nc.vector.wait_ge(att["sc"], ATT["sc"] + h + 1)
28	    nc.vector.tensor_reduce(t["max_sum"][:, h : h + 1], ps[0:LOC], AX.X, ALU.max, negate=True).then_inc(att["nm"], 1)
29	def exponential(k, n, h):
30	    nc, att, t = k.nc, k.s.att, k.t
31	    nc.scalar.wait_ge(att["nm"], ATT["nm"] + h + 1)
32	    if h >= 2:
33	        nc.scalar.wait_ge(att["st"], ATT["st"] + h - 1)
34	    nc.scalar.activation(
35	        out=t["prob"][0:LOC, h % 2, :], in_=k.arena.bank(2 * (h % 2), LOC, 768), func=ACT.Exp, bias=t["max_sum"][:, h : h + 1],
36	        accum_out=t["max_sum"][:, 12 + h : 13 + h],
37	    ).then_inc(att["ex"], 1)
38	def turn(k, n, h):
39	    nc, att, t = k.nc, k.s.att, k.t
40	    copied = "rc" if h % 2 else "mx"
41	    nc.tensor.wait_ge(att["ex"], ATT["ex"] + h + 1)
42	    if h >= 2:
43	        nc.tensor.wait_ge(att[copied], ATT[copied] + h // 2)
44	    for g in range(6):
45	        op = nc.tensor.transpose(k.arena.bank16(4 + h % 2, 128, 128, 128 * g), t["prob"][:, h % 2, 128 * g : 128 * g + 128], t["ident"][:])
46	    op.then_inc(att["st"], 1)
47	def copy(k, n, h):
48	    engine = k.nc.scalar if h % 2 else k.nc.vector
49	    att, t = k.s.att, k.t
50	    engine.wait_ge(att["st"], ATT["st"] + h + 1)
51	    if h >= 2:
52	        engine.wait_ge(att["av"], ATT["av"] + h - 1)
53	    dst, src = t["probT"][:, h % 2].rearrange("p g q -> p (g q)"), k.arena.bank16(4 + h % 2, 128, 768)
54	    if h % 2:
55	        k.nc.scalar.copy(dst, src).then_inc(att["rc"], 1)
56	    else:
57	        k.nc.vector.tensor_copy(dst, src).then_inc(att["mx"], 1)
58	def product(k, n, h):
59	    nc, s, att, t = k.nc, k.s, k.s.att, k.t
60	    if h in (0, 6):
61	        nc.tensor.wait_ge(s.rx[f"val{h // 6}"], 16)
62	    copied = "rc" if h % 2 else "mx"
63	    nc.tensor.wait_ge(att[copied], ATT[copied] + h // 2 + 1)
64	    ps = k.arena.bank(6, 128, HEAD, HEAD * h)
65	    accumulate(nc, ps, [(t["probT"][:, h % 2, g, :], t["value_all"][:, g, HEAD * h : HEAD * h + HEAD]) for g in range(6)]).then_inc(att["av"], 1)
66	def emit(k, n):
67	    nc, s, att, t = k.nc, k.s, k.s.att, k.t
68	    nc.tensor.wait_ge(s.act, n.act - 5)
69	    nc.scalar.wait_ge(s.pool, n.pool - 2)
70	    score(k, n, 0)
71	    score(k, n, 1)
72	    exponential(k, n, 0)
73	    for h in range(HEADS):
74	        if h + 1 < HEADS:
75	            exponential(k, n, h + 1)
76	        if h + 2 < HEADS:
77	            score(k, n, h + 2)
78	        if h == 0:
79	            nc.tensor.wait_ge(s.dve, n.dve - 9)
80	        elif h == 1:
81	            nc.tensor.wait_ge(s.act, n.act)
82	            conv.taps(k, n.pe, n.dve, 0, 7)
83	        elif h == 3:
84	            conv.taps(k, n.pe + 2, n.dve + 1, 1, 7)
85	        elif h == 5:
86	            conv.taps(k, n.pe + 3, n.dve + 2, 2, 7)
87	        elif h == 7:
~~~

Line 81 waits for n.act before conv.taps, and line 82 hands it n.dve; those lines hold no PE wait for n.dve itself, so whether the edge multiplies are ordered is not shown yet. This look asks whether src/ebf/conv.py, in full, waits for that count before PE reads uT.

~~~text
$ grep -rnE . src/ebf/conv.py
1:from src.common import stream
2:from src.common.mm import accumulate, cols
3:from src.common.types import ALU
4:from src.common.vec import column
5:from src.ebf.config import MID, NEAR, TAPS
6:def taps(k, pe, dve, g, bank):
7:    nc, s, t = k.nc, k.s, k.t
8:    nc.tensor.wait_ge(s.dve, dve)
9:    for c in range(4 * g, 4 * g + 4):
10:        u = t["uT"][:, c, :].rearrange("p (g q) -> p g q", g=3)
11:        op = accumulate(nc, k.arena.bank(bank, 128, MID, MID * (c % 4)), [(t["dg7"][:, c, j, :], u[:, :, j : j + NEAR]) for j in range(TAPS)])
12:    op.then_inc(s.pe, 1)
13:    nc.vector.wait_ge(s.pe, pe + 1)
14:    chunks = slice(4 * g, 4 * g + 4)
15:    a = t["aT"][:, chunks, :].rearrange("p c (g q) -> p c g q", g=3)[:, :, :, 3:37]
16:    conv = k.arena.bank(bank, 128, 4 * MID).rearrange("p (c g q) -> p c g q", c=4, g=3)
17:    nc.vector.tensor_tensor(t["gated"][:, chunks, :].rearrange("p c (g q) -> p c g q", g=3), a, conv, ALU.mult).then_inc(s.dve, 1)
18:def project(k, pe, dve, g, bank):
19:    nc, s, t = k.nc, k.s, k.t
20:    bias = cols(t["vec"], column("ebf_b_out"), 6)
21:    nc.tensor.wait_ge(s.dve, dve)
22:    for b in range(2):
23:        stream.arrived(nc.tensor, s, k.u[f"ebf_out{b}"])
24:    for m in range(3 * g, 3 * g + 3):
25:        w = lambda c: k.u[f"ebf_out{c // 6}"].tensor[:, c % 6, 128 * m : 128 * m + 128]
26:        op = accumulate(nc, k.arena.bank(bank, 128, MID, MID * (m % 3)), [(w(c), t["gated"][:, c, :]) for c in range(12)])
27:    op.then_inc(s.pe, 1)
28:    nc.vector.wait_ge(s.pe, pe + 1)
29:    for m in range(3 * g, 3 * g + 3):
30:        nc.vector.tensor_scalar(t["pairT"][:, 6 + m, :], k.arena.bank(bank, 128, MID, MID * (m % 3)), bias[m], None, ALU.add).then_inc(s.dve, 1)
~~~

src/ebf/conv.py line 8 makes PE wait for n.dve, so taps is ordered after the edges. A cure by layout must also suit the last phase. This look asks which tiles src/cerebras/plan.py places over 9600 to 15392, where aT and uT live.

~~~text
$ grep -rnE '\("[a-z_0-9]+", \[|A\.table' src/cerebras/plan.py
17:    return A.table(
21:            ("rows2", [128, 640], BF16, 9632),
22:            ("kc", [128, 2, T], BF16, 10912),
23:            ("qa2", [128, T], BF16, 11936),
24:            ("qb_raw", [128, T], BF16, 12448),
25:            ("qb2", [128, 128], BF16, 12960),
26:            ("vc", [128, 2, T], BF16, 13216),
27:            ("mask", [128, 3, T], BF16, 28448),
28:            ("prob2", [128, 3, T], BF16, 14240),
30:            ("mix_own", [128, 384], BF16, 17312),
31:            ("xs2", [128, 2, COLS], BF16, 18080),
32:            ("row_own", [128, 2, COLS + 12], BF16, 18848),
33:            ("soft", [128, 8], F32, 19680),
34:            ("mix_all", [128, 8, 384], BF16, 19712),
35:            ("row_all", [128, 8, 2, COLS + 12], BF16, 25856),
36:            ("xhat4", [128, 2, D], BF16, 32416),
37:            ("y2_all0", [128, D], BF16, 32416),
38:            ("y2_all1", [128, D], BF16, 35488),
41:            ("part", [128, 2, D], BF16, 47776),
42:            ("sum_all", [128, 8, 2, COLS], BF16, 53920),
43:            ("y2", [128, 2, COLS], BF16, 60064),
55:    out.append(Unit("cerebras_o", [128, 12, COLS], by_chunks(rows("o"), 6), PE_NORM))
~~~

Line 21 places rows2 at 9632 and lines 22-28 place kc, qa2, qb_raw, qb2, vc and prob2 up to the top of the aT and uT area. Line 86 of src/schedule.py calls cer_load.rows after attend. This look asks what src/cerebras/load.py waits for before it fills those bytes.

~~~text
$ cat -n src/cerebras/load.py | sed -n '1,50p'
1	from concourse import bass
2	from src.cerebras.config import COLS, MASKED, T
3	from src.cerebras.plan import B_DOWN, B_O, B_V
4	from src.common.types import ALU
5	from src.common.vec import column
6	def columns(k, pid):
7	    for name in ("cerebras_b_q", "cerebras_b_k"):
8	        c = column(name)
9	        for i, first in enumerate((pid % 2 * 256, 128)):
10	            row = k.t["vec_rows"][c % 128 + i : c % 128 + i + 1, c // 128, :]
11	            k.nc.sync.dma_start(out=row, in_=k.ins[name][bass.ds(first, 128)].unsqueeze(0)).then_inc(k.s.first["vec2"], 16)
12	def zero(k, n):
13	    k.nc.gpsimd.wait_ge(k.s.dve, n.dve)
14	    k.nc.gpsimd.memset(k.t["rows2"][:], 0.0).then_inc(k.s.pool, 1)
15	    return n._replace(pool=n.pool + 1)
16	def rows(k, n, pid):
17	    nc, t, ins = k.nc, k.t["rows2"], k.ins
18	    nc.sync.wait_ge(k.s.pool, n.pool)
19	    for i, first in enumerate((pid % 2 * 256, 128)):
20	        nc.sync.dma_start(out=t[0:1, B_V + 128 * i : B_V + 128 * i + 128], in_=ins["cerebras_b_v"][bass.ds(first, 128)].unsqueeze(0)).then_inc(k.s.first["row2"], 16)
21	    for col, name in ((B_O, "cerebras_b_o"), (B_DOWN, "cerebras_b_down")):
22	        nc.sync.dma_start(out=t[0:1, col : col + COLS], in_=ins[name][:].unsqueeze(0)).then_inc(k.s.first["row2"], 16)
23	def masks(k, n):
24	    nc, s, mask, par = k.nc, k.s, k.t["mask"], k.t["par"]
25	    nc.gpsimd.memset(mask[:, 0:2, :], 0.0).then_inc(s.pool, 1)
26	    nc.gpsimd.wait_ge(s.pool, n.pool + 1)
27	    for i in range(2):
28	        nc.gpsimd.affine_select(
29	            out=mask[:, i, :], in_=mask[:, i, :], compare_op=ALU.is_ge, fill=MASKED, base=128 * i, pattern=[[-1, T]], channel_multiplier=1
30	        ).then_inc(s.pool, 1)
31	    nc.vector.wait_ge(s.pool, n.pool + 3)
32	    nc.vector.tensor_scalar(mask[:, 2, :], mask[:, 0, :], par[:, 1:2], None, ALU.mult).then_inc(s.dve, 1)
33	    nc.vector.wait_ge(s.dve, n.dve + 1)
34	    nc.vector.scalar_tensor_tensor(mask[:, 2, :], mask[:, 1, :], par[:, 0:1], mask[:, 2, :], ALU.mult, ALU.add).then_inc(s.dve, 1)
35	    return n._replace(pool=n.pool + 3, dve=n.dve + 2)
36	def residual(k, pid):
37	    k.nc.sync.wait_ge(k.s.rx["seg2"], 16)
38	    rows = k.dram["y1_all"][:, bass.ds(pid % 4 * COLS, COLS)].rearrange("(i p) n -> p i n", p=128)
39	    k.nc.sync.dma_start(out=k.t["xs2"][:], in_=rows).then_inc(k.s.first["xs2"], 16)
~~~

zero waits for the DVE count after attend before rows2 is cleared, and rows waits for that clear, so a layout inside 9632 to 15392 suits those two. Exchanging aT and uT would put uT at 9632, over rinv and kept. This look asks who writes and reads rinv and kept, and on which semaphores they count.

~~~text
$ grep -rnE '"rinv"|"kept"|att\["(mv|rw|rc)"\]|s\.pool|"tmp0"' src/bertb
src/bertb/project.py:10:    nc.gpsimd.wait_ge(s.pool, n.pool)
src/bertb/project.py:12:        nc.gpsimd.memset(t[name][64:128, :], 0.0).then_inc(s.pool, 1)
src/bertb/project.py:13:    nc.gpsimd.wait_ge(s.pool, n.pool + 4)
src/bertb/project.py:15:        nc.gpsimd.memset(t["vab"][:, :, head, HEAD:], 1.0).then_inc(s.pool, 1)
src/bertb/project.py:16:    nc.gpsimd.wait_ge(s.pool, n.pool + 6)
src/bertb/project.py:18:        nc.gpsimd.memset(t[name][64:65, :], 1.0).then_inc(s.pool, 1)
src/bertb/project.py:74:    k.nc.tensor.wait_ge(k.s.pool, 4)
src/bertb/plan.py:31:        ("rinv", [64, 512], F32, 9632),
src/bertb/plan.py:32:        ("kept", [64, 2, 480], F32, 11680),
src/bertb/plan.py:39:        ("tmp0", [128, 384], F32, 15360),
src/bertb/ffn.py:14:    k.nc.gpsimd.memset(k.t["rows1"][:], 0.0).then_inc(k.s.pool, 1)
src/bertb/ffn.py:16:        k.nc.gpsimd.memset(k.t[name][:, :, LOC:], 0.0).then_inc(k.s.pool, 1)
src/bertb/ffn.py:35:    nc.tensor.wait_ge(s.pool, n.pool)
src/bertb/attend.py:35:        nc.vector.wait_ge(att["rw"], g - 7)
src/bertb/attend.py:42:        nc.tensor.wait_ge(att["mv"], c - 1)
src/bertb/attend.py:44:    nc.tensor.matmul(row, k.t["nm"][0:m, g % 8 : g % 8 + 1], k.t["ident"][0:m, 0:m], start=True, stop=True).then_inc(att["rw"], 1)
src/bertb/attend.py:47:    k.nc.scalar.wait_ge(k.s.att["rw"], unit0(c + 1))
src/bertb/attend.py:48:    k.nc.scalar.copy(k.t[f"q{head}"][64:65, q0 : q0 + nq], k.arena.bank(mix_bank(c), 1, nq, row0=64)).then_inc(k.s.att["rc"], 1)
src/bertb/attend.py:54:        nc.tensor.wait_ge(att["rc"], c + 1)
src/bertb/attend.py:77:        nc.scalar.wait_ge(att["mv"], c)
src/bertb/attend.py:78:    nc.scalar.activation(out=t["rinv"][:, 0:nq], in_=k.arena.bank(mix_bank(c), 64, nq, row0=64), func=ACT.Ln).then_inc(s.act, 1)
src/bertb/attend.py:80:    nc.scalar.activation(out=t["rinv"][:, 0:nq], in_=t["rinv"][:, 0:nq], func=ACT.Exp, scale=-1.0).then_inc(s.act, 1)
src/bertb/attend.py:84:    num, rinv = k.arena.bank(mix_bank(c), 64, nq), t["rinv"][:, 0:nq]
src/bertb/attend.py:87:        nc.vector.tensor_tensor(t["mixa"][:, q0 : q0 + nq], num, rinv, ALU.mult).then_inc(att["mv"], 1)
src/bertb/attend.py:91:        nc.vector.tensor_scalar(t["kept"][:, half, 0:nq], rinv, t["par"][0:64, 1 - half : 2 - half], None, ALU.mult).then_inc(s.dve, 1)
src/bertb/attend.py:100:        op = nc.vector.tensor_tensor(out, by(num), by(t["kept"][:, half, 0:nq]), ALU.mult)
src/bertb/attend.py:101:    op.then_inc(att["mv"], 1)
src/bertb/attend.py:120:    nc.tensor.wait_ge(s.pool, 12)
src/bertb/attend.py:156:    nc.gpsimd.wait_ge(s.att["mv"], 3)
src/bertb/attend.py:157:    nc.gpsimd.wait_ge(s.pool, n.pool)
src/bertb/attend.py:159:    nc.gpsimd.tensor_copy(send[:, :, 0:64], t["mixa"][:, 0:SEG0].rearrange("p (r q) -> p r q", r=8)).then_inc(s.pool, 1)
src/bertb/attend.py:161:    nc.gpsimd.tensor_copy(send[:, :, 64:].rearrange("p r (g q) -> p g r q", g=3), segs).then_inc(s.pool, 1)
src/bertb/attend.py:162:    nc.gpsimd.wait_ge(s.pool, n.pool + 2)
src/bertb/attend.py:166:    k.nc.gpsimd.wait_ge(k.s.att["mv"], len(CHUNKS))
src/bertb/norms.py:17:    nc.vector.wait_ge(s.pool, n.pool + 2 + shift)
src/bertb/norms.py:72:    scale(k, n._replace(dve=n.dve + 4, pool=n.pool + 2), t["tmp0"][:], ps, t["gm_bm0"][:, 0, :], t["stat"][:, 0:16])
src/bertb/norms.py:74:    nc.vector.scalar_tensor_tensor(t["y0a"][:], t["tmp0"][:], rstd, t["gm_bm0"][:, 1, :], ALU.mult, ALU.add).then_inc(s.dve, 1)
src/bertb/norms.py:80:    nc.vector.wait_ge(s.pool, n.pool)
~~~

rinv and kept are read on DVE up to the last mv count (bertb/attend.py 84-101); gpsimd waits for it at 166 before pads count s.pool, which PE awaits at ffn.py 35. That closes a new tile at 9632 against those two. This patch asks whether exchanging the two tiles, clear of send, lets the check pass.

The detector names ACT's aT write, src/ebf/gate.py line 28, against the mix0a broadcast's read of send, src/bertb/attend.py line 170. send ends at 6688 + 8*184*2 = 9632; the change put aT at 9600. gpsimd waits for s.tx 32 at src/ebf/project.py 46, but gate's wait for n.dve - 6 drops norm_m0, whose gpsimd power carried that order through DVE to PE and ACT. Step 12 writes aT chunk 0 before sum_channels waits for n.dve at step 13. Exchanging the tiles puts uT at 9632 to 12512, clear of send and tmp0, and aT at 12512 to 15392. Just aT chunk 11 (12512 + 11*240 = 15152 onward) meets tmp0's 32 bytes; it is written at step 23, after that n.dve wait. The early start stays.

~~~diff
--- a/src/ebf/plan.py
+++ b/src/ebf/plan.py
@@ -28,8 +28,8 @@
             ("rows1", [128, 2304], BF16, 0),
             ("mixn", [128, D], BF16, 4608),
             ("mixT1", [128, 6, LOC], BF16, 6144),
-            ("aT", [128, 12, LOC], BF16, 9600),
-            ("uT", [128, 12, LOC], BF16, 12480),
+            ("aT", [128, 12, LOC], BF16, 12512),
+            ("uT", [128, 12, LOC], BF16, 9632),
             ("cT", [128, 12, LOC], BF16, 15392),
             ("sq", [128, 12, LOC], BF16, 18272),
             ("mean_g", [128, LOC], F32, 21152),
~~~

The check likely passes: neither tile touches send, uT ends before tmp0, and the late aT chunk is ordered by the n.dve wait at step 13. The warm matmuls' banks stay unread, so a race there remains possible.

~~~text
tile_stack_bertb_ebf_cerebras.py: 42 modules, 1976 lines
E   concourse.bass_interp.WorkerRaceCondition: Worker process crashed during simulation: 1 (exit code 1), 2 (exit code 1), 3 (exit code 1), 4 (exit code 1), 5 (exit code 1), 6 (exit code 1), 7 (exit code 1), 8 (exit code 1)
E   Worker 1 raised bass_rust.RaceCondition: Serialization hazard (Pool instruction with Q7 core 6 writing SBUF partitions 96-111 then Pool instruction with Q7 core 0 writing SBUF partitions 96-111): the earlier instruction is Pool instruction #70 and engine Pool is only synchronized with Pool instructions through #69 when the current instruction issues; two Q7 cores both reading, or both writing, the same 16 SBUF partitions at the same time can corrupt data and hang the Pool engine (seen on trn2 hardware). Make the Pool engine wait for the earlier instruction's completion before it issues the current one.
E   Earlier instruction:
E   I-2884 :  PL TensorTensor wait:S[dve]>=86 out=[dt.float32@timed_kernel/var_g_143_set+1:[[2, 120], [1, 1]]] in=[dt.float32@timed_kernel/var_g_143_set:[[2, 120], [1, 1]], dt.float32@timed_kernel/par_99_set+4:[[8, 120], [1, 1]]] op=AluOpType.pow  update:S[pool]++1 layer=timed_kernel
E   Current instruction:
E   I-2990 :  PL Memset out=[dt.bfloat16@timed_kernel/prob_149_set+147456:[[1536, 32], [1, 1536]]] mode=Const constant=0  update:S[pool]++1 layer=timed_kernel
E   (The other workers' errors are in this exception's `raised`, and on stderr.)
1 failed
~~~

The last patch removed the send race but did not make the check pass: the detector now names gpsimd's var_g power (Pool instruction 70) and the prob memset right after it, a different cause from the first. This patch asks whether a gpsimd wait for that power's count before the memset lets the check pass.

The message names a serialization hazard: the gpsimd power on var_g in variance, src/ebf/gate.py line 53, is followed by the memset of prob[96:128] that the change put at the head of late_pads in src/ebf/taps.py. Both write partitions 96 to 111, and gpsimd has waited just through its instruction 69 when the memset issues. Before the change, late_pads began with the wait for n.dve, which follows the DVE step that waited for the power, so the next memset was ordered. Now the memset stands ahead of that wait. gate.up returns n.pool + 1, counting the power, so a wait for s.pool at n.pool orders the memset without bringing back the wait on scale's DVE steps.

~~~diff
--- a/src/ebf/taps.py
+++ b/src/ebf/taps.py
@@ -22,6 +22,7 @@
     k.nc.gpsimd.tensor_copy(k.t["sel"][:, 0:OWN].rearrange("p (g q) -> p g q", g=3), own(k.t["ident"][0:LOC, 0:LOC])).then_inc(k.s.pool, 1)
     return n._replace(pool=n.pool + 5)
 def late_pads(k, n):
+    k.nc.gpsimd.wait_ge(k.s.pool, n.pool)
     k.nc.gpsimd.memset(k.t["prob"][96:128], 0.0).then_inc(k.s.pool, 1)
     k.nc.gpsimd.wait_ge(k.s.dve, n.dve)
     k.nc.gpsimd.wait_ge(k.s.pool, n.pool + 1)
~~~

The check likely passes: the memset waits for the power's own count, and the two pads already wait for n.pool + 1. The warm matmuls' banks remain unread, so a further race there is possible.

~~~text
tile_stack_bertb_ebf_cerebras.py: 42 modules, 1977 lines
Relative error of output 0 in the simulator: 3.541e-03
Relative error of output 1 in the simulator: 5.658e-03
Relative error of output 2 in the simulator: 6.332e-03
1 passed
~~~

The fix was run again with one part left out at a time (lines of the changed kernel):
- src/ebf/plan.py:31: needed; without it: E   concourse.bass_interp.WorkerRaceCondition: Worker process crashed during simulation: 1 (exit code 1), 2 (exit code 1), 3 (exit code 1), 4 (exit code 1), 5 (exit code 1), 6 (exit code 1), 7 (exit c
- src/ebf/taps.py:25: needed; without it: E   concourse.bass_interp.WorkerRaceCondition: Worker process crashed during simulation: 1 (exit code 1), 2 (exit code 1), 3 (exit code 1), 4 (exit code 1), 5 (exit code 1), 6 (exit code 1), 7 (exit c

## Why

The change puts aT at 9600 in src/ebf/plan.py, over the last 32 bytes of send, which ends at 9632, and gate's wait for n.dve - 6 drops norm_m0's chain from gpsimd's s.tx wait. The first run names RaceCondition: ACT's aT write against the mix0a broadcast's read of send. With the tiles exchanged that pair is no longer named; no run restores the wait alone, so its share is not isolated.

The first try overlooked the prob memset, placed ahead of the n.dve wait in late_pads that led back to gpsimd's var_g power. The second run names these two; with a wait for s.pool at n.pool the check passed.

In these runs aT's write failed where it overlapped send unordered and held where it lay apart; the first Pool memset after that power failed without a wait back to it and held with one.

Read before the verdict: src/ebf/plan.py:1-75, src/bertb/plan.py:1-75, src/schedule.py:38-117, src/bertb/attend.py:118-185, src/common/exchange.py:1-60, src/ebf/gate.py:1-65, src/bertb/norms.py:1-80, src/ebf/project.py:1-80, lib/concourse/bass.py:805-872.
